# Will this change to a Trainium2 kernel pass its check?

The kernel runs 3 model parts in a row (bertb, ebf, cerebras) on the 8 cores of one Trainium2 chip. It is written with Tile and Bass and kept as a source tree under src/, which a build step joins into one file. The check builds it, runs it in the instruction-level simulator with the race detector on, and compares the outputs with a reference. The source before the change passes.

## The change

~~~diff
--- a/src/bertb/attend.py
+++ b/src/bertb/attend.py
@@ -19,7 +19,7 @@
         nc.tensor.wait_ge(att["mx"], j - 1)
     for b in range(2):
         key = 640 * half + 320 * b
-        op = nc.tensor.matmul(banks[:, b, 0:320], k.t[f"q{head}"][0:64, q : q + m], k.t[f"k{head}"][0:64, key : key + 320], start=True, stop=True)
+        op = nc.tensor.matmul(banks[:, b, 0:320], k.t[f"q{head}"][:, q : q + m], k.t[f"k{head}"][:, key : key + 320], start=True, stop=True)
     op.then_inc(att["sc"], 1)
     nc.vector.wait_ge(att["sc"], j + 1)
     nc.vector.tensor_reduce(k.t["pm"][0:m, j % 8 : j % 8 + 1], banks[:, :, 0:320], AX.XY, ALU.max).then_inc(att["mx"], 1)
@@ -109,7 +109,8 @@
     nc, s = k.nc, k.s
     nc.tensor.wait_ge(s.act, n.act)
     nc.tensor.wait_ge(s.dve, n.dve)
-    nc.tensor.wait_ge(s.pool, n.pool)
+    nc.tensor.wait_ge(s.pool, 12)
+    nc.scalar.preload_act_table_set("natural_log_exp_and_others")
     nc.scalar.wait_ge(s.pe, n.pe)
     nc.vector.wait_ge(s.pe, n.pe)
     nc.vector.memset(k.t["mixa"][:, T:], 0.0)
--- a/src/bertb/ffn.py
+++ b/src/bertb/ffn.py
@@ -12,6 +12,7 @@
     nc, s, t = k.nc, k.s, k.t
     wo = [k.u[f"bertb_wo{h}"] for h in range(2)]
     nc.tensor.wait_ge(s.first["own"], 64)
+    nc.tensor.wait_ge(s.first["rows0"], 32)
     nc.tensor.wait_ge(s.att["mx"], 2 * 16)
     for i in ORDER:
         m = TILES[i][1]
--- a/src/bertb/load.py
+++ b/src/bertb/load.py
@@ -1,23 +1,23 @@
 from concourse import bass
 from src.bertb.config import D, SEG0, SEGS, WIN
 from src.bertb.plan import B_DOWN, B_O
-from src.common import vec
-def rows_act(k):
+def first_act(k):
     nc, s, rows = k.nc, k.s, k.t["rows0"]
+    for i, name in enumerate(("bertb_w_q", "bertb_w_k", "bertb_w_v")):
+        nc.scalar.dma_start(out=k.t["wraw"][:, i], in_=k.ins[name][:, :].rearrange("(k p) n -> p k n", p=128)).then_inc(s.first["wqkv"], 16)
     for i, name in enumerate(("bertb_b_q", "bertb_b_k", "bertb_b_v")):
         nc.scalar.dma_start(out=rows[0:1, 192 * i : 192 * i + 192], in_=bass.AP(k.ins[name], 0, [[192, 1], [1, 192]])).then_inc(s.first["row"], 16)
-    for col, name in ((B_O, "bertb_b_o"), (B_DOWN, "bertb_b_down")):
-        nc.scalar.dma_start(out=rows[0:1, col : col + D], in_=bass.AP(k.ins[name], 0, [[D, 1], [1, D]])).then_inc(s.first["row"], 16)
-    vec.load(nc, s, k.ins, k.t["vec_rows"])
-    for i, name in enumerate(("bertb_g_m", "bertb_b_m")):
-        nc.scalar.dma_start(out=k.t["gm_bm"][:, i, :], in_=bass.AP(k.ins[name], 0, [[0, 120], [1, D]])).then_inc(s.first["bcast"], 16)
 def first_sync(k):
-    nc, s, x = k.nc, k.s, k.ins["bertb_x"]
-    for i, name in enumerate(("bertb_w_q", "bertb_w_k", "bertb_w_v")):
-        nc.sync.dma_start(out=k.t["wraw"][:, i], in_=k.ins[name][:, :].rearrange("(k p) n -> p k n", p=128)).then_inc(s.first["wqkv"], 16)
-    tiles = x[:, :].rearrange("(t p) d -> p t d", p=128)
+    nc, s = k.nc, k.s
+    tiles = k.ins["bertb_x"][:, :].rearrange("(t p) d -> p t d", p=128)
     for i in range(5):
         nc.sync.dma_start(out=k.t["xs"][:, 2 * i : 2 * i + 2, :], in_=tiles[:, 2 * i : 2 * i + 2, :]).then_inc(s.first[f"x{i}"], 16)
+def rows_sync(k):
+    nc, s = k.nc, k.s
+    for col, name in ((B_O, "bertb_b_o"), (B_DOWN, "bertb_b_down")):
+        nc.sync.dma_start(out=k.t["rows0"][0:1, col : col + D], in_=bass.AP(k.ins[name], 0, [[D, 1], [1, D]])).then_inc(s.first["rows0"], 16)
+    for i, name in enumerate(("bertb_g_m", "bertb_b_m")):
+        nc.sync.dma_start(out=k.t["gm_bm"][:, i, :], in_=bass.AP(k.ins[name], 0, [[0, 120], [1, D]])).then_inc(s.first["bcast"], 16)
 def own_sync(k, pid):
     nc, s, x, own, pad = k.nc, k.s, k.ins["bertb_x"], k.t["own"], k.dram["xpad"]
     last = SEG0 + 256 * (SEGS - 1) - 4
--- a/src/bertb/output.py
+++ b/src/bertb/output.py
@@ -8,7 +8,4 @@
         for g in range(3):
             row = 512 + 256 * g + 32 * rank
             to_rank0(out[row : row + 32, :], y0[40 * g + 4 : 40 * g + 36, 1, :], "out0")
-        if rank == 0:
-            k.nc.gpsimd.wait_ge(k.s.rx["out0"], SENDS * sum(exchange.engines(r) for r in range(8)))
-        k.nc.gpsimd.wait_ge(k.s.tx, exchange.ARRIVED + SENDS * exchange.engines(rank))
 
--- a/src/bertb/plan.py
+++ b/src/bertb/plan.py
@@ -10,11 +10,11 @@
         ("xT", [128, 6, PAD], BF16, 15360),
         ("wraw", [128, 3, 6, 192], BF16, 30816),
         ("wab", [128, 3, 6, 128], BF16, 37728),
-        ("ka", [65, T], BF16, 42336),
-        ("kb", [65, T], BF16, 44896),
-        ("qa", [65, T], BF16, 47456),
+        ("ka", [128, T], BF16, 42336),
+        ("kb", [128, T], BF16, 44896),
+        ("qa", [128, T], BF16, 47456),
         ("qbn", [64, PAD], BF16, 50016),
-        ("qb", [65, 8 * HALF], BF16, 52608),
+        ("qb", [128, 8 * HALF], BF16, 52608),
         ("vab", [128, 10, 2, 128], BF16, 54080),
         ("recv", [128, 8, LOC], BF16, 59200),
         ("rows0", [1, 2496], BF16, 62144),
--- a/src/bertb/project.py
+++ b/src/bertb/project.py
@@ -3,27 +3,35 @@
 from src.bertb.plan import AB, RAW
 from src.common.types import ACT, ALU
 CHUNKS = ((0, 512), (512, 512), (1024, 256))
-SELECT = 16
+SELECT = 12
+def frames(k, n):
+    nc, s, t = k.nc, k.s, k.t
+    nc.gpsimd.wait_ge(s.pool, n.pool)
+    for name in ("qa", "ka", "kb", "qb"):
+        nc.gpsimd.memset(t[name][64:128, :], 0.0).then_inc(s.pool, 1)
+    nc.gpsimd.wait_ge(s.pool, n.pool + 4)
+    for head in range(2):
+        nc.gpsimd.memset(t["vab"][:, :, head, HEAD:], 1.0).then_inc(s.pool, 1)
+    nc.gpsimd.wait_ge(s.pool, n.pool + 6)
+    for name in ("ka", "kb"):
+        nc.gpsimd.memset(t[name][64:65, :], 1.0).then_inc(s.pool, 1)
+    return n._replace(pool=n.pool + 8)
 def select(k, n):
     nc, s, t = k.nc, k.s, k.t
     h, not_h = 0, 1
-    nc.vector.memset(t["ka"][64:65, :], 1.0).then_inc(s.dve, 1)
-    nc.vector.memset(t["kb"][64:65, :], 1.0).then_inc(s.dve, 1)
-    for head in range(2):
-        nc.vector.memset(t["vab"][:, :, head, HEAD:], 1.0).then_inc(s.dve, 1)
     raw = t["rows0"][0:1, RAW:AB].rearrange("p (i c) -> p i c", i=3)
     ab = t["rows0"][0:1, AB : AB + 384].rearrange("p (i c) -> p i c", i=3)
     par = t["par"]
     pairs = [(t["wab"][:, i], t["wraw"][:, i], 128) for i in range(3)] + [(ab, raw, 1)]
     nc.vector.wait_ge(s.dve, n.dve)
     nc.vector.wait_ge(s.first["wqkv"], 48)
-    nc.vector.wait_ge(s.first["row"], 80)
+    nc.vector.wait_ge(s.first["row"], 48)
     for out, src, p in pairs:
         nc.vector.tensor_scalar(out[:, :, 0:64], src[:, :, 0:64], par[0:p, not_h : not_h + 1], None, ALU.mult).then_inc(s.dve, 1)
     for out, src, p in pairs:
         nc.vector.tensor_copy(out[:, :, 64:128], src[:, :, 64:128]).then_inc(s.dve, 1)
     for i, (out, src, p) in enumerate(pairs):
-        nc.vector.wait_ge(s.dve, n.dve + 5 + i)
+        nc.vector.wait_ge(s.dve, n.dve + 1 + i)
         nc.vector.scalar_tensor_tensor(out[:, :, 0:64], src[:, :, 128:192], par[0:p, h : h + 1], out[:, :, 0:64], ALU.mult, ALU.add).then_inc(s.dve, 1)
     return n._replace(dve=n.dve + SELECT)
 def transposes(k, n, lo, hi):
@@ -47,7 +55,7 @@
 def groups_before(i):
     return i + 3 * (i // 4)
 def evacs(i):
-    return i // 2 + 1 + 3 * (i // 4)
+    return i // 2 + 1 + 3 * (i // 4) + (SELECT if i % 2 == 0 and i >= 4 else 0)
 def chunk(k, n, c):
     nc, s, t = k.nc, k.s, k.t
     lo, size = CHUNKS[c]
@@ -57,14 +65,14 @@
         g = 3 * c + j
         bank = 4 + g % 4
         pe = n.pe + done + g + 1
-        before = n._replace(act=n.act + done // 2 + g, dve=n.dve + done // 2 + g)
+        before = n._replace(act=n.act + done // 2 + g, dve=n.dve + SELECT + done // 2 + g)
         if j == 0:
             nc.tensor.wait_ge(s.act, before.act)
             nc.tensor.wait_ge(s.dve, before.dve)
         elif g >= 4:
             was = n.act + min(4 * ((g - 4) // 3) + 4, 10) // 2 + g - 3
             nc.tensor.wait_ge(s.act, was)
-            nc.tensor.wait_ge(s.dve, was - n.act + n.dve)
+            nc.tensor.wait_ge(s.dve, was - n.act + n.dve + SELECT)
         if j < 2:
             w = 1 - j
             ps = k.arena.bank(bank, 128, size)
@@ -94,11 +102,12 @@
             nc.scalar.copy(out[64:128], v[64:128]).then_inc(s.act, 1)
 def emit(k, n):
     k.nc.tensor.wait_ge(k.s.pool, 4)
-    k.nc.tensor.wait_ge(k.s.dve, n.dve)
     for c in range(3):
         transposes(k, n, 4 * c, min(4 * c + 4, 10))
+        if c == 0:
+            select(k, n._replace(dve=n.dve + 2))
         chunk(k, n, c)
-    return n._replace(pe=n.pe + 19, act=n.act + 14, dve=n.dve + 14)
+    return n._replace(pe=n.pe + 19, act=n.act + 14, dve=n.dve + 14 + SELECT)
 def half_of_b(k, n):
     nc, s, par = k.nc, k.s, k.t["par"]
     nc.vector.memset(k.t["qbn"][:, T:], 0.0).then_inc(s.dve, 1)
--- a/src/cerebras/output.py
+++ b/src/cerebras/output.py
@@ -1,13 +1,10 @@
 from src.cerebras.config import COLS
 from src.common import exchange
 SENDS = 2
-def send(k, n, sent):
+def send(k, n):
     k.nc.gpsimd.wait_ge(k.s.dve, n.dve)
     k.nc.gpsimd.wait_ge(k.s.act, n.act)
     for rank, to_rank0 in exchange.arms(k):
         for i in range(2):
             to_rank0(k.dram["y2"][128 * i : 128 * i + 128, COLS * rank : COLS * rank + COLS], k.t["y2"][:, i, :], "out2")
-        if rank == 0:
-            k.nc.gpsimd.wait_ge(k.s.rx["out2"], SENDS * sum(exchange.engines(r) for r in range(8)))
-        k.nc.gpsimd.wait_ge(k.s.tx, sent(rank) + SENDS * exchange.engines(rank))
 
--- a/src/cerebras/plan.py
+++ b/src/cerebras/plan.py
@@ -24,7 +24,7 @@
             ("qb_raw", [128, T], BF16, 12448),
             ("qb2", [128, 128], BF16, 12960),
             ("vc", [128, 2, T], BF16, 13216),
-            ("mask", [128, 3, T], BF16, 74048),
+            ("mask", [128, 3, T], BF16, 28320),
             ("prob2", [128, 3, T], BF16, 14240),
             ("prob2T", [128, 3, 2, 128], BF16, 15776),
             ("mix_own", [128, 384], BF16, 17312),
--- a/src/common/consts.py
+++ b/src/common/consts.py
@@ -17,8 +17,9 @@
             ("stat", [128, 32], F32, 3968),
         ],
     )
+def load_id(nc, s, t):
+    nc.sync.dma_start(out=t["pid"][:], in_=bass.AP(nc.partition_id_tensor, 0, [[0, 128], [1, 1]])).then_inc(s.first["pid"], 16)
 def emit(nc, s, n, t):
-    nc.sync.dma_start(out=t["pid"][:], in_=bass.AP(nc.partition_id_tensor, 0, [[0, 128], [1, 1]])).then_inc(s.first["pid"], 16)
     nc.vector.memset(t["vec_rows"][:], 0.0).then_inc(s.dve, 1)
     nc.vector.memset(t["ones"][:], 1.0).then_inc(s.dve, 1)
     nc.vector.memset(t["par"][:, 4:5], -0.5).then_inc(s.dve, 1)
--- a/src/common/exchange.py
+++ b/src/common/exchange.py
@@ -16,6 +16,13 @@
                 out_ap=out, in_ap=in_, remote_sem=k.s.rx[sem], local_sem=k.s.tx, pid=to.pnc, routing_id=to.rid, dma_engine_mask=mask
             )
         yield rank, send
+def finish(k, broadcasts, sends):
+    for arm in k.nc.gpsimd.switch_core_id(n=128):
+        rank = arm.logical % N_CORE
+        if rank == 0:
+            for sem, count in sends:
+                k.nc.gpsimd.wait_ge(k.s.rx[sem], count * sum(engines(r) for r in range(N_CORE)))
+        k.nc.gpsimd.wait_ge(k.s.tx, ARRIVED * broadcasts + engines(rank) * sum(count for _, count in sends))
 def engines(rank):
     return 16 if rank < 4 else 8
 
--- a/src/common/sems.py
+++ b/src/common/sems.py
@@ -12,7 +12,7 @@
     tx: object
 ATT = ("sc", "mx", "nm", "rw", "rc", "st", "ex", "av", "mv")
 RX = ("mix0", "key0", "key1", "val0", "val1", "hand", "mix2", "row2", "stat2", "sum2", "out0", "out1", "out2", "seg2")
-FIRST = ("pid", "wqkv", "x0", "x1", "x2", "x3", "x4", "vec", "row", "xpad", "own", "bcast", "pbpad", "row1", "row2", "vec2", "xs2", "ebf_bias0", "ebf_bias1")
+FIRST = ("pid", "wqkv", "x0", "x1", "x2", "x3", "x4", "vec", "row", "rows0", "xpad", "own", "bcast", "pbpad", "row1", "row2", "vec2", "xs2", "ebf_bias0", "ebf_bias1")
 def alloc(tc):
     new = tc.alloc_semaphore
     return Sems(
--- a/src/common/vec.py
+++ b/src/common/vec.py
@@ -16,11 +16,11 @@
         c += n
     raise KeyError(name)
 def load(nc, s, ins, rows):
-    nc.scalar.wait_ge(s.dve, 1)
+    nc.sync.wait_ge(s.dve, 1)
     for name, n in COLUMNS:
         if name and name not in BY_CORE:
             c = column(name)
-            nc.scalar.dma_start(out=rows[c % 128 : c % 128 + n, c // 128, :], in_=bass.AP(ins[name], 0, [[128, n], [1, 128]])).then_inc(
+            nc.sync.dma_start(out=rows[c % 128 : c % 128 + n, c // 128, :], in_=bass.AP(ins[name], 0, [[128, n], [1, 128]])).then_inc(
                 s.first["vec"], 16
             )
 def transpose(nc, s, n, arena, rows, ident, vec, bank):
--- a/src/ebf/gate.py
+++ b/src/ebf/gate.py
@@ -4,13 +4,13 @@
 from src.common.vec import column
 from src.ebf.config import CH, EPS, LOC
 ORDER = tuple(range(12, 24)) + tuple(range(12))
-SUM_AT, SQ_AT = 18, 24
+SUM_AT = 18
 def up(k, n):
     nc, s, t = k.nc, k.s, k.t
     bias = cols(t["vec"], column("ebf_b_in"), 24)
     for i, h in enumerate(ORDER):
         if i == SUM_AT:
-            sum_channels(k, n, t["uT"], 4, n.act + 12)
+            sum_channels(k, n)
             center(k, n)
         w = k.u[f"ebf_in{h // 6}"]
         if h % 6 == 0:
@@ -25,15 +25,12 @@
         nc.scalar.wait_ge(s.pe, n.pe + i + 1 + (i >= SUM_AT))
         dst = t["uT"][:, h - 12, :] if h >= 12 else t["aT"][:, h, :]
         nc.scalar.activation(out=dst, in_=ps, func=ACT.Gelu_apprx_tanh, bias=bias[h]).then_inc(s.act, 1)
-    nc.tensor.wait_ge(s.dve, n.dve + 3)
-    sum_channels(k, n, t["sq"], 5, 0)
     scale(k, n)
-    return n._replace(pe=n.pe + 26, act=n.act + 24, dve=n.dve + 19, pool=n.pool + 1)
-def sum_channels(k, n, x, bank, act):
-    if act:
-        k.nc.tensor.wait_ge(k.s.act, act)
+    return n._replace(pe=n.pe + 27, act=n.act + 24, dve=n.dve + 20, pool=n.pool + 1)
+def sum_channels(k, n):
+    k.nc.tensor.wait_ge(k.s.act, n.act + 12)
     ones = k.t["ones"][:, 0:128]
-    accumulate(k.nc, k.arena.bank(bank, 128, LOC), [(ones, x[:, c, :]) for c in range(12)]).then_inc(k.s.pe, 1)
+    accumulate(k.nc, k.arena.bank(4, 128, LOC), [(ones, k.t["uT"][:, c, :]) for c in range(12)]).then_inc(k.s.pe, 1)
 def everywhere(stat):
     return stat.unsqueeze(1).broadcast_to([128, 12, LOC])
 def center(k, n):
@@ -46,17 +43,25 @@
     nc.vector.tensor_tensor(t["sq"][:], t["cT"][:], t["cT"][:], ALU.mult).then_inc(s.dve, 1)
 def scale(k, n):
     nc, s, t = k.nc, k.s, k.t
+    nc.tensor.wait_ge(s.dve, n.dve + 3)
+    var = k.arena.bank(5, LOC, 1)
+    accumulate(nc, var, [(t["sq"][:, c, :], t["ones"][:, 0:1]) for c in range(12)]).then_inc(s.pe, 1)
     nc.vector.wait_ge(s.pe, n.pe + 26)
-    nc.vector.tensor_scalar(t["mean_g"][:], k.arena.bank(5, 128, LOC), 1.0 / CH, EPS, ALU.mult, ALU.add).then_inc(s.dve, 1)
+    nc.vector.tensor_scalar(t["var_g"][:, 0:1], var, 1.0 / CH, EPS, ALU.mult, ALU.add).then_inc(s.dve, 1)
     nc.gpsimd.wait_ge(s.dve, n.dve + 4)
-    nc.gpsimd.tensor_tensor(t["rstd_g"][:], t["mean_g"][:], t["par"][:, 4:5].broadcast_to([128, LOC]), ALU.pow).then_inc(s.pool, 1)
+    nc.gpsimd.tensor_tensor(t["var_g"][:, 1:2], t["var_g"][:, 0:1], t["par"][0:LOC, 4:5], ALU.pow).then_inc(s.pool, 1)
     nc.vector.wait_ge(s.pool, n.pool + 1)
-    nc.vector.tensor_tensor(t["cT"][:], t["cT"][:], everywhere(t["rstd_g"][:]), ALU.mult).then_inc(s.dve, 1)
+    nc.vector.tensor_scalar(t["diag_g"][:], t["ident"][0:LOC, 0:LOC], t["var_g"][:, 1:2], None, ALU.mult).then_inc(s.dve, 1)
+    nc.tensor.wait_ge(s.dve, n.dve + 5)
+    rstd = k.arena.bank(4, 128, LOC)
+    accumulate(nc, rstd, [(t["ones_f"][0:LOC, :], t["diag_g"][:])]).then_inc(s.pe, 1)
+    nc.vector.wait_ge(s.pe, n.pe + 27)
+    nc.vector.tensor_tensor(t["cT"][:], t["cT"][:], everywhere(rstd), ALU.mult).then_inc(s.dve, 1)
     gain, bias = cols(t["vec"], column("ebf_g_s"), 12), cols(t["vec"], column("ebf_b_s"), 12)
-    nc.vector.wait_ge(s.dve, n.dve + 5)
+    nc.vector.wait_ge(s.dve, n.dve + 6)
     for c in range(12):
         nc.vector.tensor_scalar(t["uT"][:, c, :], t["cT"][:, c, :], gain[c], bias[c], ALU.mult, ALU.add).then_inc(s.dve, 1)
-    nc.vector.wait_ge(s.dve, n.dve + 17)
+    nc.vector.wait_ge(s.dve, n.dve + 18)
     for side, edge in ((2, slice(0, 4)), (3, slice(LOC - 4, LOC))):
         nc.vector.tensor_scalar(t["uT"][:, :, edge], t["uT"][:, :, edge], t["par"][:, side : side + 1], None, ALU.mult).then_inc(s.dve, 1)
 
--- a/src/ebf/output.py
+++ b/src/ebf/output.py
@@ -1,13 +1,10 @@
 from src.common import exchange
 SENDS = 3
-def send(k, n, sent):
+def send(k, n):
     k.nc.gpsimd.wait_ge(k.s.dve, n.dve)
     k.nc.gpsimd.wait_ge(k.s.act, n.act)
     for rank, to_rank0 in exchange.arms(k):
         for g in range(3):
             row = 256 * g + 32 * rank
             to_rank0(k.dram["y1"][row : row + 32, :], k.t["y1"][32 * g : 32 * g + 32, :], "out1")
-        if rank == 0:
-            k.nc.gpsimd.wait_ge(k.s.rx["out1"], SENDS * sum(exchange.engines(r) for r in range(8)))
-        k.nc.gpsimd.wait_ge(k.s.tx, sent(rank) + SENDS * exchange.engines(rank))
 
--- a/src/ebf/plan.py
+++ b/src/ebf/plan.py
@@ -9,7 +9,7 @@
 PE_VALUES = PE_KEYS + 6
 PE_QUERIES = PE_VALUES + 2
 PE_GATE = PE_QUERIES + 6
-PE_CONV = PE_GATE + 26
+PE_CONV = PE_GATE + 27
 PE_GATE_OUT = PE_CONV + 3
 PE_ATTEND = PE_GATE_OUT + 6
 PE_PROJECT = PE_ATTEND + 2
@@ -34,10 +34,12 @@
             ("cT", [128, 12, LOC], BF16, 15392),
             ("sq", [128, 12, LOC], BF16, 18272),
             ("mean_g", [128, LOC], F32, 21152),
-            ("rstd_g", [128, LOC], F32, 21632),
+            ("var_g", [LOC, 2], F32, 21632),
+            ("diag_g", [LOC, LOC], F32, 27840),
             ("gated", [128, 12, MID], BF16, 22112),
             ("pairT", [128, 12, MID], BF16, 24576),
-            ("mT", [128, 12, OWN], BF16, 27040),
+            ("mT", [128, 12, OWN], BF16, 15392),
+            ("ones_f", [128, 128], F32, 27328),
             ("prob", [128, 2, D], BF16, 29344),
             ("probT", [128, 2, 6, 128], BF16, 32416),
             ("key_all", [128, 8, 6, OWN], BF16, 35648),
@@ -48,15 +50,15 @@
             ("key_own", [128, 6, OWN], BF16, 58496),
             ("value_own", [OWN, D], BF16, 59648),
             ("qT", [128, 6, LOC], BF16, 61184),
-            ("x2", [OWN, D], BF16, 62624),
-            ("xhat2", [OWN, D], BF16, 64160),
-            ("h2T", [128, 6, OWN], BF16, 65696),
-            ("hid1T", [128, 12, OWN], BF16, 66848),
-            ("y1", [OWN, D], BF16, 69152),
-            ("hand_all", [128, 8, 6, 32], BF16, 70688),
-            ("max_sum", [LOC, 24], F32, 73760),
-            ("sel", [LOC, OWN], BF16, 73856),
-            ("ha_own", [128, 6, OWN], BF16, 66848),
+            ("x2", [OWN, D], BF16, 62720),
+            ("xhat2", [OWN, D], BF16, 64256),
+            ("h2T", [128, 6, OWN], BF16, 65792),
+            ("hid1T", [128, 12, OWN], BF16, 66944),
+            ("y1", [OWN, D], BF16, 61184),
+            ("hand_all", [128, 8, 6, 32], BF16, 69248),
+            ("max_sum", [LOC, 24], F32, 27232),
+            ("sel", [LOC, OWN], BF16, 27040),
+            ("ha_own", [128, 6, OWN], BF16, 66944),
             ("xhat3", [32, D], BF16, 54080),
             ("hand_own", [128, 6, 32], BF16, 58496),
         ],
--- a/src/ebf/taps.py
+++ b/src/ebf/taps.py
@@ -12,8 +12,9 @@
     diagonals(k, "dg3", column("ebf_merge_taps"), 3)
     return n._replace(pool=n.pool + 13)
 def select(k, n):
+    k.nc.gpsimd.memset(k.t["ones_f"][:], 1.0).then_inc(k.s.pool, 1)
     k.nc.gpsimd.tensor_copy(k.t["sel"][:].rearrange("p (g q) -> p g q", g=3), own(k.t["ident"][0:LOC, 0:LOC])).then_inc(k.s.pool, 1)
-    return n._replace(pool=n.pool + 1)
+    return n._replace(pool=n.pool + 2)
 def diagonals(k, out, first, taps):
     t, shape = k.t, [128, taps, 128]
     for c in range(12):
--- a/src/schedule.py
+++ b/src/schedule.py
@@ -36,20 +36,22 @@
 def bertb(k, pid):
     nc, s, t = k.nc, k.s, k.t
     n = Counts()
+    consts.load_id(nc, s, t)
+    load.first_act(k)
     load.first_sync(k)
     n = consts.emit(nc, s, n, t)
-    load.rows_act(k)
+    load.rows_sync(k)
     load.own_sync(k, pid)
-    nc.sync.wait_ge(s.dve, 1)
+    vec.load(nc, s, k.ins, t["vec_rows"])
     cer_load.columns(k, pid)
     ebf_load.position_bias(k)
     stream.load(nc, s, [u for u in k.u.values() if u.after <= bertb_plan.PE_OUT])
-    n = project.select(k, n)
+    n = project.frames(k, n)
     n = project.emit(k, n)
     n = project.half_of_b(k, n)
+    n = attend.emit(k, n)
     n = vec.transpose(nc, s, n, k.arena, t["vec_rows"], t["ident"], t["vec"], 0)
     n = taps.gate(k, n)
-    n = attend.emit(k, n)
     n = attend.windows_of_a(k, n)
     nc.gpsimd.wait_ge(s.att["mv"], len(attend.CHUNKS))
     nc.gpsimd.wait_ge(s.pool, n.pool)
@@ -64,14 +66,14 @@
     ffn.up(k, n)
     n = ffn.down(k, before_up)
     n = ffn.norm_m(k, n)
-    output.send(k, n)
+    n = taps.select(k, n)
     return n
 def ebf(k, n, pid):
     n = norm_in.emit(k, n)
-    n = taps.select(k, n)
     n = ebf_project.keys(k, n)
     n = ebf_project.values(k, n)
     ebf_project.send(k, n)
+    output.send(k, n)
     n = ebf_project.queries(k, n)
     n = gate.up(k, n)
     n = conv.taps(k, n)
@@ -86,11 +88,11 @@
     before_up = n
     mlp.up(k, n)
     n = mlp.down(k, before_up)
-    sent = lambda rank: exchange.ARRIVED * 5 + output.SENDS * exchange.engines(rank)
-    ebf_output.send(k, n, sent)
+    n = hand.emit(k, n)
+    ebf_output.send(k, n)
+    return n
+def cerebras(k, n, pid):
     n = cer_load.masks(k, n)
-    return hand.emit(k, n)
-def cerebras(k, n, pid):
     cer_load.residual(k, pid)
     n = cer_project.gains(k, n)
     n = cer_project.emit(k, n)
@@ -100,8 +102,8 @@
     n = cer_mlp.up(k, n)
     n = cer_mlp.down(k, n)
     n = cer_mlp.total(k, n)
-    sent = lambda rank: exchange.ARRIVED * 11 + (output.SENDS + ebf_output.SENDS) * exchange.engines(rank)
-    cer_output.send(k, n, sent)
+    cer_output.send(k, n)
+    exchange.finish(k, 11, (("out0", output.SENDS), ("out1", ebf_output.SENDS), ("out2", cer_output.SENDS)))
 def store(tc, outs, dram):
     nc = tc.nc
     with tc.If(nc.partition_id() == 0):
~~~

## Review

No result has been printed yet. The change moves tiles in the ebf and cerebras plans, gives four tiles of the bertb plan 128 partitions, reorders engines in bertb, and recounts semaphores. In which order do the bertb phases run on the unchanged source?

~~~text
$ cat -n src/schedule.py | sed -n '1,80p'
1	from contextlib import ExitStack
2	from src.bertb import attend, ffn, load, output, project
3	from src.bertb import plan as bertb_plan
4	from src.cerebras import attend as cer_attend
5	from src.cerebras import load as cer_load
6	from src.cerebras import mlp as cer_mlp
7	from src.cerebras import out as cer_out
8	from src.cerebras import output as cer_output
9	from src.cerebras import plan as cer_plan
10	from src.cerebras import project as cer_project
11	from src.common import arena as A
12	from src.common import consts, exchange, sems, stream, vec
13	from src.common.kernel import Kernel
14	from src.common.types import BF16, Counts
15	from src.ebf import attend as ebf_attend
16	from src.ebf import conv, gate, hand, merge, mlp, norm_in, taps
17	from src.ebf import load as ebf_load
18	from src.ebf import output as ebf_output
19	from src.ebf import plan as ebf_plan
20	from src.ebf import project as ebf_project
21	def run(tc, ins, outs):
22	    nc = tc.nc
23	    with ExitStack() as stack:
24	        arena = A.Arena(nc, stack)
25	        t = consts.tensors(arena) | bertb_plan.tensors(arena) | ebf_plan.tensors(arena) | cer_plan.tensors(arena)
26	        shapes = {"y0": [1280, 768], "y1": [768, 768], "y2": [256, 1536], "y1_all": [256, 768], "xpad": [264, 768], "pbpad": [12, ebf_plan.PB]}
27	        dram = {name: nc.dram_tensor(f"{name}_rows", shape, BF16) for name, shape in shapes.items()}
28	        pid = nc.sync.partition_id()
29	        units = stream.place(arena, bertb_plan.units(ins) + ebf_plan.units(ins, dram["pbpad"], pid) + cer_plan.units(ins, pid))
30	        k = Kernel(nc, sems.alloc(tc), t, units, arena, ins, dram)
31	        with tc.tile_critical(name="stack", no_gpsimd_drain=True):
32	            n = bertb(k, pid)
33	            n = ebf(k, n, pid)
34	            cerebras(k, n, pid)
35	        store(tc, outs, dram)
36	def bertb(k, pid):
37	    nc, s, t = k.nc, k.s, k.t
38	    n = Counts()
39	    load.first_sync(k)
40	    n = consts.emit(nc, s, n, t)
41	    load.rows_act(k)
42	    load.own_sync(k, pid)
43	    nc.sync.wait_ge(s.dve, 1)
44	    cer_load.columns(k, pid)
45	    ebf_load.position_bias(k)
46	    stream.load(nc, s, [u for u in k.u.values() if u.after <= bertb_plan.PE_OUT])
47	    n = project.select(k, n)
48	    n = project.emit(k, n)
49	    n = project.half_of_b(k, n)
50	    n = vec.transpose(nc, s, n, k.arena, t["vec_rows"], t["ident"], t["vec"], 0)
51	    n = taps.gate(k, n)
52	    n = attend.emit(k, n)
53	    n = attend.windows_of_a(k, n)
54	    nc.gpsimd.wait_ge(s.att["mv"], len(attend.CHUNKS))
55	    nc.gpsimd.wait_ge(s.pool, n.pool)
56	    exchange.scatter(k, t["recv"][:], t["send"][:].rearrange("p r q -> p (r q)"), "mix0", "R p (S f) -> S p R f")
57	    n = taps.merge(k, n)
58	    n = ffn.project(k, n)
59	    nc.sync.wait_ge(s.pe, n.pe)
60	    ebf_load.rows(k)
61	    stream.load(nc, s, [u for u in k.u.values() if bertb_plan.PE_OUT < u.after <= ebf_plan.PE_CONV])
62	    n = ffn.norm_a(k, n)
63	    before_up = n
64	    ffn.up(k, n)
65	    n = ffn.down(k, before_up)
66	    n = ffn.norm_m(k, n)
67	    output.send(k, n)
68	    return n
69	def ebf(k, n, pid):
70	    n = norm_in.emit(k, n)
71	    n = taps.select(k, n)
72	    n = ebf_project.keys(k, n)
73	    n = ebf_project.values(k, n)
74	    ebf_project.send(k, n)
75	    n = ebf_project.queries(k, n)
76	    n = gate.up(k, n)
77	    n = conv.taps(k, n)
78	    k.nc.sync.wait_ge(k.s.dve, n.dve)
79	    cer_load.rows(k, pid)
80	    stream.load(k.nc, k.s, [u for u in k.u.values() if u.after > ebf_plan.PE_CONV])
~~~

Open hazards: the moved transposes of vec, zero rows under q and k, the DVE recount. In attend.py, what orders the first scores pass, the row that is written to partition 64, and the banks?

~~~text
$ cat -n src/bertb/attend.py | sed -n '1,78p'
1	from src.bertb.config import SEG0, T
2	from src.bertb.project import windows
3	from src.common.types import ACT, ALU, AX
4	CHUNKS = (("a", 0, 256), ("a", 256, 512), ("a", 768, 512), ("b", 256, 480), ("b", 0, 256))
5	N_KEY = T // 128
6	N_UNIT = sum(-(-q // 128) for _, _, q in CHUNKS)
7	RING = 4
8	def units(c):
9	    _, q0, nq = CHUNKS[c]
10	    return [(q0 + u, min(128, nq - u)) for u in range(0, nq, 128)]
11	def unit0(c):
12	    return sum(len(units(i)) for i in range(c))
13	def score(k, c, u, half):
14	    nc, att = k.nc, k.s.att
15	    head, (q, m) = CHUNKS[c][0], units(c)[u]
16	    j = 2 * (unit0(c) + u) + half
17	    banks = k.arena.bank(2 * (j % 2), m, 1024).rearrange("p (b x) -> p b x", b=2)
18	    if j >= 2:
19	        nc.tensor.wait_ge(att["mx"], j - 1)
20	    for b in range(2):
21	        key = 640 * half + 320 * b
22	        op = nc.tensor.matmul(banks[:, b, 0:320], k.t[f"q{head}"][0:64, q : q + m], k.t[f"k{head}"][0:64, key : key + 320], start=True, stop=True)
23	    op.then_inc(att["sc"], 1)
24	    nc.vector.wait_ge(att["sc"], j + 1)
25	    nc.vector.tensor_reduce(k.t["pm"][0:m, j % 8 : j % 8 + 1], banks[:, :, 0:320], AX.XY, ALU.max).then_inc(att["mx"], 1)
26	def negate(k, c, u):
27	    nc, att = k.nc, k.s.att
28	    m, g = units(c)[u][1], unit0(c) + u
29	    nc.vector.wait_ge(att["mx"], 2 * g + 2)
30	    if g >= 4:
31	        nc.vector.wait_ge(att["rw"], g - 3)
32	    nc.vector.tensor_reduce(k.t["nm"][0:m, g % 4 : g % 4 + 1], k.t["pm"][0:m, 2 * g % 8 : 2 * g % 8 + 2], AX.X, ALU.max, negate=True).then_inc(att["nm"], 1)
33	def turn(k, c, u):
34	    nc, att = k.nc, k.s.att
35	    m, g = units(c)[u][1], unit0(c) + u
36	    nc.tensor.wait_ge(att["nm"], g + 1)
37	    if u == 0:
38	        nc.tensor.wait_ge(att["rc"], c)
39	    row = k.arena.bank(6, 1, m, 128 * u, row0=64)
40	    nc.tensor.matmul(row, k.t["nm"][0:m, g % 4 : g % 4 + 1], k.t["ident"][0:m, 0:m], start=True, stop=True).then_inc(att["rw"], 1)
41	def row_copy(k, c):
42	    head, q0, nq = CHUNKS[c]
43	    k.nc.scalar.wait_ge(k.s.att["rw"], unit0(c + 1))
44	    k.nc.scalar.copy(k.t[f"q{head}"][64:65, q0 : q0 + nq], k.arena.bank(6, 1, nq, row0=64)).then_inc(k.s.att["rc"], 1)
45	def turned(k, c, i):
46	    nc, att = k.nc, k.s.att
47	    head, q0, nq = CHUNKS[c]
48	    e = N_KEY * c + i
49	    if i == 0:
50	        nc.tensor.wait_ge(att["rc"], c + 1)
51	    if e >= 2:
52	        nc.tensor.wait_ge(att["ex"], e - 1)
53	    nc.tensor.matmul(
54	        k.arena.bank(4 + e % 2, 128, nq), k.t[f"k{head}"][:, 128 * i : 128 * i + 128], k.t[f"q{head}"][:, q0 : q0 + nq], start=True, stop=True
55	    ).then_inc(att["st"], 1)
56	def exponential(k, c, i):
57	    nc, att = k.nc, k.s.att
58	    nq, e = CHUNKS[c][2], N_KEY * c + i
59	    nc.scalar.wait_ge(att["st"], e + 1)
60	    if e >= RING:
61	        nc.scalar.wait_ge(att["av"], e - RING + 1)
62	    nc.scalar.activation(out=k.t["pt"][:, e % RING, 0:nq], in_=k.arena.bank(4 + e % 2, 128, nq), func=ACT.Exp).then_inc(att["ex"], 1)
63	def product(k, c, i):
64	    nc, att = k.nc, k.s.att
65	    head, _, nq = CHUNKS[c]
66	    e = N_KEY * c + i
67	    nc.tensor.wait_ge(att["ex"], e + 1)
68	    if i == 0:
69	        nc.tensor.wait_ge(att["mv"], c)
70	    nc.tensor.matmul(
71	        k.arena.bank(7, 128, nq), k.t["vab"][:, i, "ab".index(head), :], k.t["pt"][:, e % RING, 0:nq], start=i == 0, stop=i == N_KEY - 1
72	    ).then_inc(att["av"], 1)
73	def inverse(k, n, c):
74	    nc, s, att, t = k.nc, k.s, k.s.att, k.t
75	    nq = CHUNKS[c][2]
76	    nc.scalar.wait_ge(att["av"], N_KEY * (c + 1))
77	    if c:
78	        nc.scalar.wait_ge(att["mv"], c)
~~~

Lines 11 to 44 show that row_copy of a chunk follows all its turn matmuls through att rw, and that score precedes turn through att mx and nm, so partition 64 of q is still zero in the columns that a chunk scores if the fill is ordered. What does the rest of attend.py count, above all at the pool wait?

~~~text
$ cat -n src/bertb/attend.py | sed -n '76,147p'
76	    nc.scalar.wait_ge(att["av"], N_KEY * (c + 1))
77	    if c:
78	        nc.scalar.wait_ge(att["mv"], c)
79	    nc.scalar.activation(out=t["rinv"][:, 0:nq], in_=k.arena.bank(7, 64, nq, row0=64), func=ACT.Ln).then_inc(s.act, 1)
80	    nc.scalar.wait_ge(s.act, n.act + 2 * c + 1)
81	    nc.scalar.activation(out=t["rinv"][:, 0:nq], in_=t["rinv"][:, 0:nq], func=ACT.Exp, scale=-1.0).then_inc(s.act, 1)
82	def mix(k, n, c):
83	    nc, s, att, t = k.nc, k.s, k.s.att, k.t
84	    head, q0, nq = CHUNKS[c]
85	    num, rinv = k.arena.bank(7, 64, nq), t["rinv"][:, 0:nq]
86	    nc.vector.wait_ge(s.act, n.act + 2 * c + 2)
87	    if head == "a":
88	        nc.vector.tensor_tensor(t["mixa"][:, q0 : q0 + nq], num, rinv, ALU.mult).then_inc(att["mv"], 1)
89	        return
90	    dve = n.dve + 2 * (c - 3)
91	    for half in range(2):
92	        nc.vector.tensor_scalar(t["kept"][:, half, 0:nq], rinv, t["par"][0:64, 1 - half : 2 - half], None, ALU.mult).then_inc(s.dve, 1)
93	    for half in range(2):
94	        nc.vector.wait_ge(s.dve, dve + 1 + half)
95	        out = t["send"][64:128]
96	        if q0 == 0:
97	            out, by = out[:, :, 32 * half : 32 * half + 32], lambda ap: ap.rearrange("p (r q) -> p r q", r=8)
98	        else:
99	            out = out[:, :, 64:].rearrange("p r (g q) -> p g r q", g=3)[:, :, :, 20 * half : 20 * half + 20]
100	            by = lambda ap: ap.rearrange("p (g r q) -> p g r q", g=3, r=8)
101	        op = nc.vector.tensor_tensor(out, by(num), by(t["kept"][:, half, 0:nq]), ALU.mult)
102	    op.then_inc(att["mv"], 1)
103	def items(c):
104	    out = [(score, c, u, half) for u in range(len(units(c))) for half in range(2)]
105	    for u in range(len(units(c))):
106	        out.insert(min(len(out), 2 * u + 4 + u), (turn, c, u))
107	    return out
108	def emit(k, n):
109	    nc, s = k.nc, k.s
110	    nc.tensor.wait_ge(s.act, n.act)
111	    nc.tensor.wait_ge(s.dve, n.dve)
112	    nc.tensor.wait_ge(s.pool, n.pool)
113	    nc.scalar.wait_ge(s.pe, n.pe)
114	    nc.vector.wait_ge(s.pe, n.pe)
115	    nc.vector.memset(k.t["mixa"][:, T:], 0.0)
116	    def run(item):
117	        f, c, u = item[0], item[1], item[2]
118	        f(k, *item[1:])
119	        if f is score and item[3] == 1:
120	            negate(k, c, u)
121	    for item in items(0):
122	        run(item)
123	    row_copy(k, 0)
124	    for c in range(len(CHUNKS)):
125	        ahead = items(c + 1) if c + 1 < len(CHUNKS) else []
126	        turned(k, c, 0)
127	        turned(k, c, 1)
128	        for i in range(N_KEY):
129	            exponential(k, c, i)
130	            for item in ahead[len(ahead) * i // 9 : len(ahead) * (i + 1) // 9] if i < 9 else []:
131	                run(item)
132	            product(k, c, i)
133	            if i + 2 < N_KEY:
134	                turned(k, c, i + 2)
135	            if i == N_KEY - 2 and ahead:
136	                row_copy(k, c + 1)
137	        inverse(k, n, c)
138	        mix(k, n, c)
139	    return n._replace(act=n.act + 2 * len(CHUNKS), dve=n.dve + 4)
140	def windows_of_a(k, n):
141	    nc, s, t = k.nc, k.s, k.t
142	    nc.gpsimd.wait_ge(s.att["mv"], 3)
143	    send = t["send"][0:64]
144	    nc.gpsimd.tensor_copy(send[:, :, 0:64], t["mixa"][:, 0:SEG0].rearrange("p (r q) -> p r q", r=8)).then_inc(s.pool, 1)
145	    segs = windows(t["mixa"], SEG0 - 4, 40).rearrange("p (g r) q -> p g r q", g=3)
146	    nc.gpsimd.tensor_copy(send[:, :, 64:].rearrange("p r (g q) -> p g r q", g=3), segs).then_inc(s.pool, 1)
147	    return n._replace(pool=n.pool + 2)
~~~

attend.py lines 108 to 139 show ten ACT and four DVE increments in emit, and no s.pe increment from there. In project.py the change recounts DVE and moves the fills to gpsimd. Which engine writes which rows of ka, kb and vab there, and under which waits?

~~~text
$ cat -n src/bertb/project.py | sed -n '1,80p'
1	from concourse import bass
2	from src.bertb.config import HEAD, SEG0, T
3	from src.bertb.plan import AB, RAW
4	from src.common.types import ACT, ALU
5	CHUNKS = ((0, 512), (512, 512), (1024, 256))
6	SELECT = 16
7	def select(k, n):
8	    nc, s, t = k.nc, k.s, k.t
9	    h, not_h = 0, 1
10	    nc.vector.memset(t["ka"][64:65, :], 1.0).then_inc(s.dve, 1)
11	    nc.vector.memset(t["kb"][64:65, :], 1.0).then_inc(s.dve, 1)
12	    for head in range(2):
13	        nc.vector.memset(t["vab"][:, :, head, HEAD:], 1.0).then_inc(s.dve, 1)
14	    raw = t["rows0"][0:1, RAW:AB].rearrange("p (i c) -> p i c", i=3)
15	    ab = t["rows0"][0:1, AB : AB + 384].rearrange("p (i c) -> p i c", i=3)
16	    par = t["par"]
17	    pairs = [(t["wab"][:, i], t["wraw"][:, i], 128) for i in range(3)] + [(ab, raw, 1)]
18	    nc.vector.wait_ge(s.dve, n.dve)
19	    nc.vector.wait_ge(s.first["wqkv"], 48)
20	    nc.vector.wait_ge(s.first["row"], 80)
21	    for out, src, p in pairs:
22	        nc.vector.tensor_scalar(out[:, :, 0:64], src[:, :, 0:64], par[0:p, not_h : not_h + 1], None, ALU.mult).then_inc(s.dve, 1)
23	    for out, src, p in pairs:
24	        nc.vector.tensor_copy(out[:, :, 64:128], src[:, :, 64:128]).then_inc(s.dve, 1)
25	    for i, (out, src, p) in enumerate(pairs):
26	        nc.vector.wait_ge(s.dve, n.dve + 5 + i)
27	        nc.vector.scalar_tensor_tensor(out[:, :, 0:64], src[:, :, 128:192], par[0:p, h : h + 1], out[:, :, 0:64], ALU.mult, ALU.add).then_inc(s.dve, 1)
28	    return n._replace(dve=n.dve + SELECT)
29	def transposes(k, n, lo, hi):
30	    nc, s, t = k.nc, k.s, k.t
31	    for i in range(lo, hi):
32	        bank = i % 4
33	        nc.tensor.wait_ge(s.first[f"x{i // 2}"], 16)
34	        if i >= 4:
35	            nc.tensor.wait_ge(s.act if i % 2 else s.dve, (n.act if i % 2 else n.dve) + evacs(i - 4))
36	        for c in range(6):
37	            op = nc.tensor.transpose(k.arena.bank16(bank, 128, 128, 128 * c), t["xs"][:, i, 128 * c : 128 * c + 128], t["ident"][:])
38	        op.then_inc(s.pe, 1)
39	        src = k.arena.bank16(bank, 128, 768).rearrange("p (c q) -> p c q", c=6)
40	        dst = t["xT"][:, :, 128 * i : 128 * i + 128]
41	        if i % 2:
42	            nc.scalar.wait_ge(s.pe, n.pe + groups_before(i) + 1)
43	            nc.scalar.copy(dst, src).then_inc(s.act, 1)
44	        else:
45	            nc.vector.wait_ge(s.pe, n.pe + groups_before(i) + 1)
46	            nc.vector.tensor_copy(dst, src).then_inc(s.dve, 1)
47	def groups_before(i):
48	    return i + 3 * (i // 4)
49	def evacs(i):
50	    return i // 2 + 1 + 3 * (i // 4)
51	def chunk(k, n, c):
52	    nc, s, t = k.nc, k.s, k.t
53	    lo, size = CHUNKS[c]
54	    tiles = size // 128
55	    done = min(4 * c + 4, 10)
56	    for j in range(3):
57	        g = 3 * c + j
58	        bank = 4 + g % 4
59	        pe = n.pe + done + g + 1
60	        before = n._replace(act=n.act + done // 2 + g, dve=n.dve + done // 2 + g)
61	        if j == 0:
62	            nc.tensor.wait_ge(s.act, before.act)
63	            nc.tensor.wait_ge(s.dve, before.dve)
64	        elif g >= 4:
65	            was = n.act + min(4 * ((g - 4) // 3) + 4, 10) // 2 + g - 3
66	            nc.tensor.wait_ge(s.act, was)
67	            nc.tensor.wait_ge(s.dve, was - n.act + n.dve)
68	        if j < 2:
69	            w = 1 - j
70	            ps = k.arena.bank(bank, 128, size)
71	            for c6 in range(6):
72	                nc.tensor.matmul(ps, t["wab"][:, w, c6, :], t["xT"][:, c6, lo : lo + size], start=c6 == 0, stop=False)
73	            nc.tensor.matmul(ps, t["rows0"][0:1, AB + 128 * w : AB + 128 * w + 128], t["ones"][0:1, 0:size], start=False, stop=True).then_inc(s.pe, 1)
74	        else:
75	            for i in range(tiles):
76	                ps = k.arena.bank(bank, 128, 128, 128 * i)
77	                for c6 in range(6):
78	                    nc.tensor.matmul(ps, t["xT"][:, c6, lo + 128 * i : lo + 128 * i + 128], t["wab"][:, 2, c6, :], start=c6 == 0, stop=False)
79	                op = nc.tensor.matmul(ps, t["ones"][0:1, 0:128], t["rows0"][0:1, AB + 256 : AB + 384], start=False, stop=True)
80	            op.then_inc(s.pe, 1)
~~~

Project lines 49 to 67 hold counts that the change alters. Which rows do the evacuations of the chunks and half_of_b write, and with how many increments for each engine?

~~~text
$ cat -n src/bertb/project.py | sed -n '80,121p'
80	            op.then_inc(s.pe, 1)
81	        nc.vector.wait_ge(s.pe, pe)
82	        nc.scalar.wait_ge(s.pe, pe)
83	        a, b = k.arena.bank(bank, 64, size), k.arena.bank(bank, 64, size, row0=64)
84	        if j == 0:
85	            nc.vector.tensor_copy(t["ka"][0:64, lo : lo + size], a).then_inc(s.dve, 1)
86	            nc.scalar.copy(t["kb"][0:64, lo : lo + size], b).then_inc(s.act, 1)
87	        elif j == 1:
88	            nc.vector.tensor_scalar(t["qa"][0:64, lo : lo + size], a, 0.125, None, ALU.mult).then_inc(s.dve, 1)
89	            nc.scalar.activation(out=t["qbn"][:, lo : lo + size], in_=b, func=ACT.Copy, scale=0.125).then_inc(s.act, 1)
90	        else:
91	            v = k.arena.bank(bank, 128, 128 * tiles).rearrange("p (i h c) -> p i h c", i=tiles, h=2)
92	            out = t["vab"][:, 4 * c : 4 * c + tiles, :, 0:HEAD]
93	            nc.vector.tensor_copy(out[0:64], v[0:64]).then_inc(s.dve, 1)
94	            nc.scalar.copy(out[64:128], v[64:128]).then_inc(s.act, 1)
95	def emit(k, n):
96	    k.nc.tensor.wait_ge(k.s.pool, 4)
97	    k.nc.tensor.wait_ge(k.s.dve, n.dve)
98	    for c in range(3):
99	        transposes(k, n, 4 * c, min(4 * c + 4, 10))
100	        chunk(k, n, c)
101	    return n._replace(pe=n.pe + 19, act=n.act + 14, dve=n.dve + 14)
102	def half_of_b(k, n):
103	    nc, s, par = k.nc, k.s, k.t["par"]
104	    nc.vector.memset(k.t["qbn"][:, T:], 0.0).then_inc(s.dve, 1)
105	    nc.vector.wait_ge(s.act, n.act)
106	    nc.vector.wait_ge(s.dve, n.dve + 1)
107	    out = k.t["qb"][0:64, :]
108	    tokens = k.t["qbn"][:, 0:SEG0].rearrange("p (r q) -> p r q", r=8)
109	    parts = (
110	        (out[:, 0:256].rearrange("p (r q) -> p r q", r=8), lambda half: tokens[:, :, 32 * half : 32 * half + 32]),
111	        (out[:, 256:].rearrange("p (w q) -> p w q", w=24), lambda half: windows(k.t["qbn"], SEG0 - 4 + 20 * half, 20)),
112	    )
113	    for dst, src in parts:
114	        nc.vector.tensor_scalar(dst, src(0), par[0:64, 1:2], None, ALU.mult).then_inc(s.dve, 1)
115	    for i, (dst, src) in enumerate(parts):
116	        nc.vector.wait_ge(s.dve, n.dve + 2 + i)
117	        nc.vector.scalar_tensor_tensor(dst, src(1), par[0:64, 0:1], dst, ALU.mult, ALU.add).then_inc(s.dve, 1)
118	    return n._replace(dve=n.dve + 5)
119	def windows(tensor, first, width):
120	    rows, cols = tensor.shape
121	    return bass.AP(tensor, first, [[cols, rows], [32, 24], [1, width]])
~~~

The recount closes on project.py lines 29 to 101: with 12 increments of select after two evacuations, evacs and the chunk waits meet the intended increments, and rows 0 to 63 and 64 to 127 stay apart. PE no longer waits for DVE first. Which engine fills ident in consts.py, and with how many pool increments?

~~~text
$ cat -n src/common/consts.py | sed -n '1,42p'
1	from concourse import bass
2	from src.common import arena as A
3	from src.common.types import ALU, BF16, F32, U32
4	def tensors(arena):
5	    return A.table(
6	        arena, A.CONST, A.DIAG,
7	        [
8	            ("ident", [128, 128], BF16, 0),
9	            ("flip", [128, 120], BF16, 256),
10	            ("ones", [128, 512], BF16, 512),
11	            ("vec", [128, 384], F32, 1536),
12	            ("vec_rows", [128, 3, 128], BF16, 3072),
13	            ("par", [128, 8], F32, 3840),
14	            ("pid", [128, 1], U32, 3872),
15	            ("pid_f", [128, 1], F32, 3904),
16	            ("bit", [128, 1], U32, 3936),
17	            ("stat", [128, 32], F32, 3968),
18	        ],
19	    )
20	def emit(nc, s, n, t):
21	    nc.sync.dma_start(out=t["pid"][:], in_=bass.AP(nc.partition_id_tensor, 0, [[0, 128], [1, 1]])).then_inc(s.first["pid"], 16)
22	    nc.vector.memset(t["vec_rows"][:], 0.0).then_inc(s.dve, 1)
23	    nc.vector.memset(t["ones"][:], 1.0).then_inc(s.dve, 1)
24	    nc.vector.memset(t["par"][:, 4:5], -0.5).then_inc(s.dve, 1)
25	    nc.gpsimd.memset(t["ident"][:], 0.0).then_inc(s.pool, 1)
26	    nc.gpsimd.memset(t["flip"][:], 0.0).then_inc(s.pool, 1)
27	    nc.gpsimd.wait_ge(s.pool, n.pool + 2)
28	    for name, base, step, width in (("ident", 0, -1, 128), ("flip", -119, 1, 120)):
29	        nc.gpsimd.affine_select(
30	            out=t[name][:], in_=t[name][:], compare_op=ALU.not_equal, fill=1.0, base=base, pattern=[[step, width]], channel_multiplier=1
31	        ).then_inc(s.pool, 1)
32	    par, pid_f = t["par"], t["pid_f"]
33	    nc.vector.wait_ge(s.first["pid"], 16)
34	    nc.vector.tensor_copy(pid_f[:], t["pid"][:]).then_inc(s.dve, 1)
35	    nc.vector.tensor_scalar(t["bit"][:], t["pid"][:], 1, None, ALU.bitwise_and).then_inc(s.dve, 1)
36	    nc.vector.wait_ge(s.dve, n.dve + 5)
37	    nc.vector.tensor_scalar(par[:, 2:3], pid_f[:], 0.5, None, ALU.is_gt).then_inc(s.dve, 1)
38	    nc.vector.tensor_scalar(par[:, 3:4], pid_f[:], 6.5, None, ALU.is_lt).then_inc(s.dve, 1)
39	    nc.vector.tensor_copy(par[:, 0:1], t["bit"][:]).then_inc(s.dve, 1)
40	    nc.vector.wait_ge(s.dve, n.dve + 8)
41	    nc.vector.tensor_scalar(par[:, 1:2], par[:, 0:1], -1.0, 1.0, ALU.mult, ALU.add).then_inc(s.dve, 1)
42	    return n._replace(pool=n.pool + 4, dve=n.dve + 9)
~~~

The transpose of the vector columns now follows the attention. Which PSUM bank, which waits and which engine does vec.transpose use?

~~~text
$ cat -n src/common/vec.py | sed -n '1,33p'
1	from concourse import bass
2	COLUMNS = [
3	    ("bertb_b_up", 24), ("ebf_g_a", 6), ("ebf_b_a", 6), ("ebf_g_g", 6), ("ebf_b_g", 6), ("ebf_b_q", 6), ("ebf_b_k", 6),
4	    ("ebf_b_in", 24), ("ebf_b_o", 6), ("ebf_b_out", 6), ("bertb_g_a", 6), ("bertb_b_a", 6), ("ebf_g_m", 6), ("ebf_b_m", 6), (None, 8),
5	    ("ebf_g_s", 12), ("ebf_b_s", 12), ("ebf_taps", 84), ("ebf_b_mup", 12), (None, 8),
6	    ("ebf_merge_taps", 36), ("cerebras_g_a", 12), ("cerebras_b_a", 12), ("cerebras_g_m", 12), ("cerebras_b_m", 12),
7	    ("cerebras_b_q", 2), ("cerebras_b_k", 2), ("cerebras_b_up", 6), (None, 34),
8	]
9	BY_CORE = ("cerebras_b_q", "cerebras_b_k")
10	N_DMA = sum(name is not None for name, _ in COLUMNS) - len(BY_CORE)
11	def column(name):
12	    c = 0
13	    for other, n in COLUMNS:
14	        if other == name:
15	            return c
16	        c += n
17	    raise KeyError(name)
18	def load(nc, s, ins, rows):
19	    nc.scalar.wait_ge(s.dve, 1)
20	    for name, n in COLUMNS:
21	        if name and name not in BY_CORE:
22	            c = column(name)
23	            nc.scalar.dma_start(out=rows[c % 128 : c % 128 + n, c // 128, :], in_=bass.AP(ins[name], 0, [[128, n], [1, 128]])).then_inc(
24	                s.first["vec"], 16
25	            )
26	def transpose(nc, s, n, arena, rows, ident, vec, bank):
27	    nc.tensor.wait_ge(s.first["vec"], 16 * N_DMA)
28	    nc.tensor.wait_ge(s.first["vec2"], 64)
29	    for i in range(3):
30	        nc.tensor.transpose(arena.bank16(bank, 128, 128, 128 * i), rows[:, i, :], ident[:]).then_inc(s.pe, 1)
31	    nc.vector.wait_ge(s.pe, n.pe + 3)
32	    nc.vector.tensor_copy(vec[:], arena.bank16(bank, 128, 384)).then_inc(s.dve, 1)
33	    return n._replace(pe=n.pe + 3, dve=n.dve + 1)
~~~

In ffn.py the change adds a wait on rows0. Which lines read own, rows0 and the PSUM banks after attention, and what guards the bank that vec.transpose used?

~~~text
$ cat -n src/bertb/ffn.py | sed -n '1,70p'
1	from src.bertb.config import D, EPS, LOC, TILES
2	from src.bertb.plan import B_DOWN, B_O
3	from src.common import norm, stream, transpose
4	from src.common.types import ACT, ALU
5	from src.common.vec import column
6	ORDER = (1, 0)
7	def pair(k, bank, m):
8	    return k.arena.bank(bank, m, 1024).rearrange("p (b x) -> p b x", b=2)[:, :, 0:384]
9	def halves(ap):
10	    return ap.rearrange("p (b x) -> p b x", b=2)
11	def project(k, n):
12	    nc, s, t = k.nc, k.s, k.t
13	    wo = [k.u[f"bertb_wo{h}"] for h in range(2)]
14	    nc.tensor.wait_ge(s.first["own"], 64)
15	    nc.tensor.wait_ge(s.att["mx"], 2 * 16)
16	    for i in ORDER:
17	        m = TILES[i][1]
18	        for b in range(2):
19	            ps = pair(k, 2 * i, m)[:, b]
20	            nc.tensor.matmul(ps, t["ident"][0:m, 0:m], t["own"][0:m, i, 384 * b : 384 * b + 384], start=True, stop=False)
21	            nc.tensor.matmul(ps, t["ones"][0:1, 0:m], t["rows0"][0:1, B_O + 384 * b : B_O + 384 * b + 384], start=False, stop=False)
22	    for w in wo:
23	        stream.arrived(nc.tensor, s, w)
24	    nc.tensor.wait_ge(s.rx["mix0"], 16)
25	    for i in ORDER:
26	        first, m = TILES[i]
27	        for r in range(8):
28	            for b in range(2):
29	                op = nc.tensor.matmul(
30	                    pair(k, 2 * i, m)[:, b], t["recv"][:, r, first : first + m], wo[r % 2].tensor[:, r // 2, 384 * b : 384 * b + 384], start=False, stop=r == 7
31	                )
32	        op.then_inc(s.pe, 1)
33	    return n._replace(pe=n.pe + 2)
34	def norm_a(k, n):
35	    nc, s, t = k.nc, k.s, k.t
36	    gain = [t["vec"][:, column("bertb_g_a") + c : column("bertb_g_a") + c + 1] for c in range(6)]
37	    bias = [t["vec"][:, column("bertb_b_a") + c : column("bertb_b_a") + c + 1] for c in range(6)]
38	    for o, i in enumerate(ORDER):
39	        m = TILES[i][1]
40	        nc.vector.wait_ge(s.pe, n.pe - 1 + o)
41	        norm.stats(nc, s, n.dve + 3 * o, n.pool + 3 * o, pair(k, 2 * i, m), t["stat"], m, 16 * i, EPS, t["par"])
42	    for o, i in enumerate(ORDER):
43	        m = TILES[i][1]
44	        nc.scalar.wait_ge(s.pool, n.pool + 3 * o + 3)
45	        norm.normalize(nc, s, halves(t["zhat"][0:m, i, :]), pair(k, 2 * i, m), t["stat"], m, 16 * i)
46	    for o, i in enumerate(ORDER):
47	        first, m = TILES[i]
48	        outs = [t["x1T"][:, c, first : first + m] for c in range(6)]
49	        nc.tensor.wait_ge(s.act, n.act + o + 1)
50	        transpose.to_psum(nc, s, k.arena, t["zhat"][:, i, :], t["ident"], m, (4 + 2 * o, 5 + 2 * o))
51	        nc.vector.wait_ge(s.pe, n.pe + 2 * o + 1)
52	        transpose.out_dve(nc, s, k.arena, outs, gain, bias, m, 4 + 2 * o)
53	        nc.scalar.wait_ge(s.pe, n.pe + 2 * o + 2)
54	        transpose.out_act(nc, s, k.arena, outs, gain, bias, m, 5 + 2 * o)
55	    return n._replace(dve=n.dve + 12, pool=n.pool + 6, act=n.act + 8, pe=n.pe + 4)
56	def up(k, n):
57	    nc, s, t = k.nc, k.s, k.t
58	    nc.tensor.wait_ge(s.dve, n.dve)
59	    nc.tensor.wait_ge(s.act, n.act)
60	    for h in range(24):
61	        w = k.u[f"bertb_up{h // 6}"]
62	        if h % 6 == 0:
63	            stream.arrived(nc.tensor, s, w)
64	        if h >= 4:
65	            nc.tensor.wait_ge(s.act, n.act + h - 3)
66	        ps = k.arena.bank(h % 4, 128, LOC)
67	        for c in range(6):
68	            op = nc.tensor.matmul(ps, w.tensor[:, c, 128 * (h % 6) : 128 * (h % 6) + 128], t["x1T"][:, c, :], start=c == 0, stop=c == 5)
69	        op.then_inc(s.pe, 1)
70	        nc.scalar.wait_ge(s.pe, n.pe + h + 1)
~~~

ffn.py lines 12 to 21, with the wait on rows0 that the diff adds, show PE filling banks 0 and 1 for i=0 after waits on own, rows0 and att mx alone, while vec.py line 32 has DVE read bank 0 after attention. A new hazard opens: that read may lose its guard. Are bank and bank16 of arena.py the same memory?

~~~text
$ cat -n src/common/arena.py | sed -n '1,33p'
1	from src.common.types import BF16, F32, U8
2	BASE = 16512
3	SLOT = 9216
4	N_SLOT = 11
5	CONST = BASE + N_SLOT * SLOT
6	CONST_BYTES = 4096
7	DIAG = CONST + CONST_BYTES
8	DIAG_BYTES = 30720
9	WORK = DIAG + DIAG_BYTES
10	END = 229344
11	BANK = 512
12	class Arena:
13	    def __init__(self, nc, stack):
14	        self.nc = nc
15	        stack.enter_context(nc.sbuf_tensor("slab", [128, END - BASE], U8))
16	        self.psum = nc.alloc_psum_tensor("psum", [128, 8 * BANK], F32)
17	        self.psum16 = self.psum[:].bitcast(BF16)
18	    def place(self, name, shape, dtype, offset):
19	        assert BASE <= offset and offset % 32 == 0, (name, offset)
20	        return self.nc.alloc_sbuf_tensor_at(name, shape, dtype, offset=offset)
21	    def bank(self, b, rows, cols, lo=0, row0=0):
22	        return self.psum[row0 : row0 + rows, b * BANK + lo : b * BANK + lo + cols]
23	    def bank16(self, b, rows, cols, lo=0):
24	        return self.psum16[0:rows, 2 * b * BANK + lo : 2 * b * BANK + lo + cols]
25	def table(arena, base, limit, rows):
26	    out = {}
27	    for name, shape, dtype, offset in rows:
28	        size = 4 if dtype == F32 else 2
29	        for n in shape[1:]:
30	            size *= n
31	        assert base + offset + size <= limit, (name, base + offset + size, limit)
32	        out[name] = arena.place(name, shape, dtype, base + offset)
33	    return out
~~~

arena.py lines 16 to 24 answer that bank and bank16 are one PSUM tensor, so vec.transpose and ffn.project share bytes in bank 0. Which lines of the docs say what the race detector compares and which orders it accepts?

~~~text
$ grep -rnE '[Rr]ace detect|data race|happens.before|race_detect' docs
(library or docs, not printed)
~~~

The grep pointed to 02-psum.md lines 189 and 206: when two engines use the same 32-partition quadrant of one bank without an order, the simulator's race detector reports a conflict. The bank 0 hazard stays open until every wait of PE is known. For the PE chain of bertb, which waits stand in src/bertb, and does any line there make PE wait after vec.transpose for the DVE copy?

~~~text
$ grep -rnE 'tensor\.wait_ge|nc\.tensor, s' src/bertb
src/bertb/project.py:33:        nc.tensor.wait_ge(s.first[f"x{i // 2}"], 16)
src/bertb/project.py:35:            nc.tensor.wait_ge(s.act if i % 2 else s.dve, (n.act if i % 2 else n.dve) + evacs(i - 4))
src/bertb/project.py:62:            nc.tensor.wait_ge(s.act, before.act)
src/bertb/project.py:63:            nc.tensor.wait_ge(s.dve, before.dve)
src/bertb/project.py:66:            nc.tensor.wait_ge(s.act, was)
src/bertb/project.py:67:            nc.tensor.wait_ge(s.dve, was - n.act + n.dve)
src/bertb/project.py:96:    k.nc.tensor.wait_ge(k.s.pool, 4)
src/bertb/project.py:97:    k.nc.tensor.wait_ge(k.s.dve, n.dve)
src/bertb/ffn.py:14:    nc.tensor.wait_ge(s.first["own"], 64)
src/bertb/ffn.py:15:    nc.tensor.wait_ge(s.att["mx"], 2 * 16)
src/bertb/ffn.py:23:        stream.arrived(nc.tensor, s, w)
src/bertb/ffn.py:24:    nc.tensor.wait_ge(s.rx["mix0"], 16)
src/bertb/ffn.py:49:        nc.tensor.wait_ge(s.act, n.act + o + 1)
src/bertb/ffn.py:58:    nc.tensor.wait_ge(s.dve, n.dve)
src/bertb/ffn.py:59:    nc.tensor.wait_ge(s.act, n.act)
src/bertb/ffn.py:63:            stream.arrived(nc.tensor, s, w)
src/bertb/ffn.py:65:            nc.tensor.wait_ge(s.act, n.act + h - 3)
src/bertb/ffn.py:87:            stream.arrived(nc.tensor, s, w)
src/bertb/ffn.py:88:        nc.tensor.wait_ge(s.act, n.act + h + 1)
src/bertb/attend.py:19:        nc.tensor.wait_ge(att["mx"], j - 1)
src/bertb/attend.py:36:    nc.tensor.wait_ge(att["nm"], g + 1)
src/bertb/attend.py:38:        nc.tensor.wait_ge(att["rc"], c)
src/bertb/attend.py:50:        nc.tensor.wait_ge(att["rc"], c + 1)
src/bertb/attend.py:52:        nc.tensor.wait_ge(att["ex"], e - 1)
src/bertb/attend.py:67:    nc.tensor.wait_ge(att["ex"], e + 1)
src/bertb/attend.py:69:        nc.tensor.wait_ge(att["mv"], c)
src/bertb/attend.py:110:    nc.tensor.wait_ge(s.act, n.act)
src/bertb/attend.py:111:    nc.tensor.wait_ge(s.dve, n.dve)
src/bertb/attend.py:112:    nc.tensor.wait_ge(s.pool, n.pool)
~~~

In docs/trainium-docs/memories/02-psum.md, lines 185 to 212, does the page say that a PE write beside an unordered DVE read of one bank is reported, as the earlier grep suggested?

~~~text
$ cat -n docs/trainium-docs/memories/02-psum.md | sed -n '185,212p'
(library or docs, not printed)
~~~

docs/trainium-docs/memories/02-psum.md answers yes: the detector reports two engines that use the same 32-partition quadrant of one bank without an order. Does the check report a race on bank 0?

## Verdict

1. The change moves vec.transpose from before attend.emit to after it. PE writes PSUM bank 0 (vec.py line 30), and DVE copies it to vec (line 32).
2. Before, attend.py line 111 made PE wait for s.dve through that copy. Now that wait comes before the transposes.
3. The next PE work is ffn.project. Before its bank 0 fill for i=0 (ffn.py lines 16 to 21), PE waits for own, rows0 and att mx 32. The DVE copy increments none of these; the mix0 wait stands later, at line 24. bank and bank16 are one tensor (arena.py lines 16 to 24). The copy also stands behind the last mix on DVE, so PE likely overtakes it: a data race, the heaviest risk.
4. The DVE recount closes: SELECT is 12 after two evacuations, and evacs and the chunk waits match (project.py lines 29 to 101).
5. Partition 64 closes: row_copy follows the scores through rw (attend.py lines 33 to 44), and PE waits for pool 12, which is 4 plus 8.
6. The moved ebf tiles and the fp32 matmul of the gate were not followed to each reader and weigh less.

Forecast: data race.

## The check

~~~text
tile_stack_bertb_ebf_cerebras.py: 41 modules, 1854 lines
E   concourse.bass_interp.WorkerRaceCondition: Worker process crashed during simulation: 1 (exit code 1), 2 (exit code 1), 3 (exit code 1), 4 (exit code 1), 5 (exit code 1), 6 (exit code 1), 7 (exit code 1), 8 (exit code 1)
E   Worker 1 raised bass_rust.PsumBankConflict: PSUM bank conflict (core 0): DVE READ(psum) and the earlier PE WRITE(psum) both use PSUM bank 0, partitions 0-31, and nothing orders them: the earlier instruction is PE instruction #360 and engine DVE is only synchronized with PE instructions through #355. Two engines may not access one 2048-byte PSUM bank within the same 32-partition quadrant at the same time, reads included and whether or not their bytes overlap (here partitions 0-63 on PE and 0-127 on DVE): the bank is one single-ported RAM per partition and the hardware does not arbitrate. On trn2 the NEFF runs to completion and NRT reports TRAINIUM_NC_ERROR_TYPE_PSUM_COLLISION (NRT_EXEC_COMPLETED_WITH_ERR, code 1004), a colliding read can return corrupted data and a colliding Activation or DVE write is mostly dropped; measured for every pairing of a PE write, an Activation read or write and a DVE read or write in one block, clean across quadrants and across banks. Order the two with a semaphore wait, or put them on different banks. (neuron-cc's scheduler fences such pairs, in a pas
E   Prior Instruction I-1332 :  PE Matmult out=[dt.float32@psum_set:[[4096, 64], [1, 384]]] in=[dt.bfloat16@timed_kernel/own_116_set:[[1536, 64], [1, 384]], dt.bfloat16@timed_kernel/ident_94_set:[[128, 64], [1, 64]]] start_tensor_calc=True stop_tensor_calc=False tile_size=(64, 64) tile_position=(0, 0)  layer=timed_kernel
E   Current Instruction I-1291 : DVE TensorCopy wait:S[pe]>=22 out=[dt.float32@timed_kernel/vec_97_set:[[384, 128], [1, 384]]] in=[dt.bfloat16@psum_set:[[8192, 128], [1, 384]]]  update:S[dve]++1 layer=timed_kernel
E   Prior WRITE AP: PhysicalAccessPattern(ap=[[4096, 64], [1, 384]], offset=0, dtype=dt.float32, dynamic_ap_info=None, memref='psum', memsetref='psum_set', shape_register=None, bass_ap=None)
E   Current READ AP: PhysicalAccessPattern(ap=[[8192, 128], [1, 384]], offset=0, dtype=dt.bfloat16, dynamic_ap_info=None, memref='psum', memsetref='psum_set', shape_register=None, bass_ap=None)
E   Prior Instruction Traceback:
E     File "test_sim_stack_bertb_ebf_cerebras.py", line 1161, in test_tile_stack_bertb_ebf_cerebras
E       _rtest()
E     File "test_sim_stack_bertb_ebf_cerebras.py", line 867, in test_tile_stack_bertb_ebf_cerebras
E       _ret = tile_stack_bertb_ebf_cerebras_kernel(tc, ins, outs)
E     File "src/main.py:15, in tile_stack_bertb_ebf_cerebras_kernel
E       schedule__run(tc, ins, outs)
E     File "src/schedule.py:32, in schedule__run
E       n = schedule__bertb(k, pid)
E     File "src/schedule.py:60, in schedule__bertb
E       n = bertb_ffn__project(k, n)
E     File "src/bertb/ffn.py:21, in bertb_ffn__project
E       nc.tensor.matmul(ps, t["ident"][0:m, 0:m], t["own"][0:m, i, 384 * b : 384 * b + 384], start=True, stop=False)
E   Current Instruction Traceback:
E     File "test_sim_stack_bertb_ebf_cerebras.py", line 1161, in test_tile_stack_bertb_ebf_cerebras
E       _rtest()
E     File "test_sim_stack_bertb_ebf_cerebras.py", line 867, in test_tile_stack_bertb_ebf_cerebras
E       _ret = tile_stack_bertb_ebf_cerebras_kernel(tc, ins, outs)
E     File "src/main.py:15, in tile_stack_bertb_ebf_cerebras_kernel
E       schedule__run(tc, ins, outs)
E     File "src/schedule.py:32, in schedule__run
E       n = schedule__bertb(k, pid)
E     File "src/schedule.py:53, in schedule__bertb
E       n = common_vec__transpose(nc, s, n, k.arena, t["vec_rows"], t["ident"], t["vec"], 0)
E     File "src/common/vec.py:32, in common_vec__transpose
E       nc.vector.tensor_copy(vec[:], arena.bank16(bank, 128, 384)).then_inc(s.dve, 1)
E   (The other workers' errors are in this exception's `raised`, and on stderr.)
1 failed
~~~

## Finding the cause

The check reports PsumBankConflict on bank 0 between ffn.py line 21 and vec.py line 32. Bank 4 is a candidate: attend.py line 67 makes PE await all 50 exponentials. Its next user is norm_a. Does norm.py make that user follow the DVE copy?

~~~text
$ cat -n src/common/norm.py | sed -n '1,23p'
1	from src.common.types import ACT, ALU
2	MEAN, VAR, RSTD, SHIFT = 12, 13, 14, 15
3	REGION = 16
4	def stats(nc, s, dve, pool, x, stat, m, base, eps, par, shift=True):
5	    st = stat[0:m, base : base + 12].rearrange("p (a b) -> p a b", a=2)
6	    for i in range(2):
7	        nc.vector.bn_stats(out=st[:, i, :], in_=x[:, i, :]).then_inc(s.dve, 1)
8	    nc.vector.wait_ge(s.dve, dve + 2)
9	    nc.vector.bn_aggr(out=stat[0:m, base + MEAN : base + VAR + 1], in_=st).then_inc(s.dve, 1)
10	    rstd(nc, s, dve + 3, pool, stat, m, base, eps, par)
11	    if shift:
12	        col = lambda c: stat[0:m, base + c : base + c + 1]
13	        nc.gpsimd.wait_ge(s.pool, pool + 2)
14	        nc.gpsimd.tensor_scalar(col(SHIFT), col(MEAN), col(RSTD), -1.0, ALU.mult, ALU.mult).then_inc(s.pool, 1)
15	def rstd(nc, s, dve, pool, stat, m, base, eps, par):
16	    col = lambda c: stat[0:m, base + c : base + c + 1]
17	    nc.gpsimd.wait_ge(s.dve, dve)
18	    nc.gpsimd.tensor_scalar(col(VAR), col(VAR), eps, None, ALU.add).then_inc(s.pool, 1)
19	    nc.gpsimd.wait_ge(s.pool, pool + 1)
20	    nc.gpsimd.tensor_tensor(col(RSTD), col(VAR), par[0:m, 4:5], ALU.pow).then_inc(s.pool, 1)
21	def normalize(nc, s, out, x, stat, m, base):
22	    col = lambda c: stat[0:m, base + c : base + c + 1]
23	    nc.scalar.activation(out=out, in_=x, func=ACT.Identity, bias=col(SHIFT), scale=col(RSTD)).then_inc(s.act, 1)
~~~

norm.py lines 17 to 23 answer yes: gpsimd waits for DVE, ACT waits for gpsimd in norm_a, and PE waits for ACT at ffn.py line 49. Bank 4 thus needs no new wait. Does the check pass, or does a further fault appear once the transposes leave bank 0?

The message names PSUM bank 0: DVE reads it in vec.py line 32, and PE had written it in ffn.py line 21 with no order between the two. The change moved vec.transpose behind attend.emit, so the PE wait for s.dve at the head of attend.emit no longer covers the copy of vec. PE transposes into bank 0, then starts the own fill of ffn.project, waiting for own, rows0 and att mx, none of which the copy increments. On bank 4, PE has awaited all 50 exponentials through product, so the ACT reads are over. The next writer, the norm_a transposes, waits for ACT, which waits for gpsimd, which waits for DVE statistics issued after the copy. The own fill keeps its early start.

~~~diff
--- a/src/schedule.py
+++ b/src/schedule.py
@@ -50,7 +50,7 @@
     n = project.emit(k, n)
     n = project.half_of_b(k, n)
     n = attend.emit(k, n)
-    n = vec.transpose(nc, s, n, k.arena, t["vec_rows"], t["ident"], t["vec"], 0)
+    n = vec.transpose(nc, s, n, k.arena, t["vec_rows"], t["ident"], t["vec"], 4)
     n = taps.gate(k, n)
     n = attend.windows_of_a(k, n)
     nc.gpsimd.wait_ge(s.att["mv"], len(attend.CHUNKS))
~~~

The conflict on bank 0 should go away, and no conflict on bank 4 should take its place. The check likely passes; the risk that weighs most is a race on hand_own over key_own, whose order without the tx wait was left open.

~~~text
tile_stack_bertb_ebf_cerebras.py: 41 modules, 1854 lines
E   concourse.bass_interp.WorkerRaceCondition: Worker process crashed during simulation: 1 (exit code 1), 2 (exit code 1), 3 (exit code 1), 4 (exit code 1), 5 (exit code 1), 6 (exit code 1), 7 (exit code 1), 8 (exit code 1)
E   Worker 1 raised bass_rust.RaceCondition: Single-core race (core 0)
E   WRITE(timed_kernel/hand_own_166) without proper synchronization with prior op READ(timed_kernel/key_own_153) that updates tx to 32, but this WRITE only waited on tx >= 0. The prior op reads the source of core 0's remote-DMA group 1: 8 of 8 directions arrived; core 0 semaphore 143: arrival value 2, this WRITE is ordered after 16; core 4 semaphore 143: arrival value 16, this WRITE is ordered after 0; core 6 semaphore 143: arrival value 16, this WRITE is ordered after 0; core 7 semaphore 143: arrival value 16, this WRITE is ordered after 0; core 1 semaphore 143: arrival value 16, this WRITE is ordered after 0; core 2 semaphore 143: arrival value 16, this WRITE is ordered after 0; core 5 semaphore 143: arrival value 16, this WRITE is ordered after 0; core 3 semaphore 143: arrival value 16, this WRITE is ordered after 0 (semaphore values counted in increments since the start of the program).
E   Prior Instruction I-2003 :  PL RemoteDMABroadcastHostgenTriggerAnt wait:S[act]>=64 out=[dt.bfloat16@timed_kernel/key_all_148_set:[[4608, 128], [576, 8], [1, 288]]] in=[dt.bfloat16@timed_kernel/key_own_153_set:[[576, 128], [1, 288]]] contiguous_bytes=576 remote_sem=143 remote_sem_name=rx_key0 local_sem_update=SyncUpdate(sync_type='semaphore', id=156, ant_name='tx', update_mode='sem-add-imm', update_value=16, update_reg=None) src_stride_d=0 src_stride_i=262144 src_stride_j=0 dst_stride_s=1152 dst_stride_i=262144 dst_stride_j=0 dim_i=128 dim_j=1 dst_shared=False cce=0 cce_dtype=0 replica_group_size=8 port_peer_only=False  layer=timed_kernel
E   Current Instruction I-3932 : DVE TensorCopy wait:S[pe]>=139 out=[dt.bfloat16@timed_kernel/hand_own_166_set:[[192, 128], [1, 192]]] in=[dt.bfloat16@psum_set:[[8192, 128], [1, 192]]]  update:S[dve]++1 layer=timed_kernel
E   Prior READ AP: PhysicalAccessPattern(ap=[[576, 128], [1, 288]], offset=0, dtype=dt.bfloat16, dynamic_ap_info=None, memref='timed_kernel/key_own_153', memsetref='timed_kernel/key_own_153_set', shape_register=None, bass_ap=None)
E   Current WRITE AP: PhysicalAccessPattern(ap=[[192, 128], [1, 192]], offset=0, dtype=dt.bfloat16, dynamic_ap_info=None, memref='timed_kernel/hand_own_166', memsetref='timed_kernel/hand_own_166_set', shape_register=None, bass_ap=None)
E   Shadow view of prior READ:1157
E   Shadow view of current WRITE:2234
E   Prior Instruction Traceback:
E     File "test_sim_stack_bertb_ebf_cerebras.py", line 1161, in test_tile_stack_bertb_ebf_cerebras
E       _rtest()
E     File "test_sim_stack_bertb_ebf_cerebras.py", line 867, in test_tile_stack_bertb_ebf_cerebras
E       _ret = tile_stack_bertb_ebf_cerebras_kernel(tc, ins, outs)
E     File "src/main.py:15, in tile_stack_bertb_ebf_cerebras_kernel
E       schedule__run(tc, ins, outs)
E     File "src/schedule.py:33, in schedule__run
E       n = schedule__ebf(k, n, pid)
E     File "src/schedule.py:75, in schedule__ebf
E       ebf_project__send(k, n)
E     File "src/ebf/project.py:51, in ebf_project__send
E       common_exchange__gather(k, to, mine, f"key{i}", "R p f -> S p R f")
E     File "src/common/exchange.py:7, in common_exchange__gather
E       k.nc.gpsimd.remote_dma_broadcast_einops(out, in_, remote_sem=k.s.rx[sem], local_sem=k.s.tx, repeat=pattern, sizes=sizes or None)
E     File "concourse/bass.py", line 830, in remote_dma_broadcast_einops
E   Current Instruction Traceback:
E     File "test_sim_stack_bertb_ebf_cerebras.py", line 1161, in test_tile_stack_bertb_ebf_cerebras
E       _rtest()
E     File "test_sim_stack_bertb_ebf_cerebras.py", line 867, in test_tile_stack_bertb_ebf_cerebras
E       _ret = tile_stack_bertb_ebf_cerebras_kernel(tc, ins, outs)
E     File "src/main.py:15, in tile_stack_bertb_ebf_cerebras_kernel
E       schedule__run(tc, ins, outs)
E     File "src/schedule.py:33, in schedule__run
E       n = schedule__ebf(k, n, pid)
E     File "src/schedule.py:91, in schedule__ebf
E       n = ebf_hand__emit(k, n)
E     File "src/ebf/hand.py:20, in ebf_hand__emit
E       nc.vector.tensor_copy(t["hand_own"][:].rearrange("p c q -> p (c q)"), k.arena.bank16(0, 128, 6 * m)).then_inc(s.dve, 1)
E   caused by RuntimeError: in instruction I-3932: OpDebugInfo(OpDebugInfoData { op_name: None, tensorizer_id: None, filename: Some("tile_stack_bertb_ebf_cerebras.py"), lineno: Some(1451), bass_funcname: Some("ebf_hand__emit"), kernel_name: Some("test_tile_stack_bertb_ebf_cerebras:timed_kernel"), 
E   (The other workers' errors are in this exception's `raised`, and on stderr.)
1 failed
~~~

The output answers that bank 0 is cured and that hand_own over key_own now races, since no tx wait stands before hand.py line 20. Bytes 72320 to 73568 lie free in the new ebf plan. Which lines name gm_bm, pm, mixn, mixT1, xhat3, hand_own, send, key_own or value_own?

~~~text
$ grep -rnE '"(gm_bm|pm|mixn|mixT1|xhat3|hand_own|send|key_own|value_own)"' src
src/ebf/hand.py:14:    norm.normalize(nc, s, t["xhat3"][:], x, t["stat"], m, 0)
src/ebf/hand.py:17:        op = nc.tensor.transpose(k.arena.bank16(0, 128, m, m * c), t["xhat3"][:, 128 * c : 128 * c + 128], t["ident"][0:m, 0:m])
src/ebf/hand.py:20:    nc.vector.tensor_copy(t["hand_own"][:].rearrange("p c q -> p (c q)"), k.arena.bank16(0, 128, 6 * m)).then_inc(s.dve, 1)
src/ebf/hand.py:22:    exchange.gather(k, t["hand_all"][:].rearrange("p r c q -> p r (c q)"), t["hand_own"][:].rearrange("p c q -> p (c q)"), "hand", "R p f -> S p R f")
src/ebf/project.py:19:        dst = t["key_own"][:, m, :].rearrange("p (g q) -> p g q", g=3)
src/ebf/project.py:40:    nc.vector.tensor_copy(t["value_own"][:, 0:384], pair(k.arena, 4, OWN)[:, 0]).then_inc(s.dve, 1)
src/ebf/project.py:42:    nc.scalar.copy(t["value_own"][:, 384:], pair(k.arena, 4, OWN)[:, 1]).then_inc(s.act, 1)
src/ebf/project.py:50:        to, mine = t["key_all"][:, :, part].rearrange("p r m q -> p r (m q)"), t["key_own"][:, part].rearrange("p m q -> p (m q)")
src/ebf/project.py:56:        exchange.gather(k, t["value_all"][:, :, part], t["value_own"][:, part], f"val{i}", "R (g i) f -> S (R i) g f", g=6)
src/ebf/merge.py:13:        op = nc.tensor.transpose(k.arena.bank16(c // 3, 128, LOC, LOC * (c % 3)), t["mixn"][0:LOC, 128 * c : 128 * c + 128], t["ident"][0:LOC, 0:LOC])
src/ebf/merge.py:16:    flat = lambda b: t["mixT1"][:, 3 * b : 3 * b + 3, :].rearrange("p c q -> p (c q)")
src/ebf/merge.py:28:        accumulate(nc, ps, [(w.tensor[:, c, 128 * m : 128 * m + 128], near(t["mixT1"][:, c, :])) for c in range(6)]).then_inc(s.pe, 1)
src/ebf/plan.py:30:            ("mixn", [128, D], BF16, 4608),
src/ebf/plan.py:31:            ("mixT1", [128, 6, LOC], BF16, 6144),
src/ebf/plan.py:50:            ("key_own", [128, 6, OWN], BF16, 58496),
src/ebf/plan.py:51:            ("value_own", [OWN, D], BF16, 59648),
src/ebf/plan.py:62:            ("xhat3", [32, D], BF16, 54080),
src/ebf/plan.py:63:            ("hand_own", [128, 6, 32], BF16, 58496),
src/ebf/attend.py:81:    nc.vector.tensor_tensor(t["mixn"][0:LOC, :].rearrange("p (h e) -> p h e", h=HEADS), mix, sums.unsqueeze(2).broadcast_to([LOC, HEADS, HEAD]), ALU.mult).then_inc(s.dve, 1)
src/schedule.py:58:    exchange.scatter(k, t["recv"][:], t["send"][:].rearrange("p r q -> p (r q)"), "mix0", "R p (S f) -> S p R f")
src/bertb/plan.py:22:        ("gm_bm", [120, 2, D], BF16, 70208),
src/bertb/plan.py:23:        ("pm", [128, 8], F32, 73280),
src/bertb/plan.py:30:        ("send", [128, 8, LOC], BF16, 6688),
src/bertb/ffn.py:110:        nc.vector.scalar_tensor_tensor(halves(tmp), ps, col(norm.MEAN), halves(t["gm_bm"][0:m, 0, :]), ALU.subtract, ALU.mult).then_inc(s.dve, 1)
src/bertb/ffn.py:113:        nc.vector.scalar_tensor_tensor(t["y0"][0:m, i, :], tmp, col(norm.RSTD), t["gm_bm"][0:m, 1, :], ALU.mult, ALU.add).then_inc(s.dve, 1)
src/bertb/attend.py:25:    nc.vector.tensor_reduce(k.t["pm"][0:m, j % 8 : j % 8 + 1], banks[:, :, 0:320], AX.XY, ALU.max).then_inc(att["mx"], 1)
src/bertb/attend.py:32:    nc.vector.tensor_reduce(k.t["nm"][0:m, g % 4 : g % 4 + 1], k.t["pm"][0:m, 2 * g % 8 : 2 * g % 8 + 2], AX.X, ALU.max, negate=True).then_inc(att["nm"], 1)
src/bertb/attend.py:95:        out = t["send"][64:128]
src/bertb/attend.py:144:    send = t["send"][0:64]
src/bertb/load.py:20:        nc.sync.dma_start(out=k.t["gm_bm"][:, i, :], in_=bass.AP(k.ins[name], 0, [[0, 120], [1, D]])).then_inc(s.first["bcast"], 16)
~~~

In the plans the mixT1 tile, which ebf/merge.py fills from mixn, lies over send, the source of mix0. Does ebf/attend.py make the writer of mixn wait for keys from the other cores first?

~~~text
$ cat -n src/ebf/attend.py | sed -n '10,82p'
10	    bias = k.u[f"ebf_bias{h // 6}"]
11	    if h % 6 == 0:
12	        stream.arrived(nc.tensor, s, bias)
13	    if h >= 2:
14	        nc.tensor.wait_ge(att["ex"], ATT["ex"] + h - 1)
15	    ps = k.arena.bank(2 * (h % 2), LOC, 768)
16	    for g in range(3):
17	        window = bias.tensor[:, h % 6, 256 * g : 256 * g + 256].rearrange("p (r a i) -> p a r i", r=8, a=2)
18	        op = accumulate(nc, ps[:, 256 * g : 256 * g + 256], [(t["flip"][0:LOC, :], window)], start=g != 1, stop=False)
19	    if h % 6 == 5:
20	        op.then_inc(s.pe, 1)
21	    if h in (0, 6):
22	        nc.tensor.wait_ge(s.rx[f"key{h // 6}"], 16)
23	    for g in range(3):
24	        keys = rows_of(t["key_all"], h)[:, :, h // 2, 32 * g : 32 * g + 32].rearrange("p r (a i) -> p a r i", a=2)
25	        op = accumulate(nc, ps[:, 256 * g : 256 * g + 256], [(rows_of(t["qT"], h)[:, h // 2, :], keys)], start=False, stop=g != 0)
26	    op.then_inc(att["sc"], 1)
27	    nc.vector.wait_ge(att["sc"], ATT["sc"] + h + 1)
28	    nc.vector.tensor_reduce(t["max_sum"][:, h : h + 1], ps, AX.X, ALU.max, negate=True).then_inc(att["nm"], 1)
29	def exponential(k, n, h):
30	    nc, att, t = k.nc, k.s.att, k.t
31	    nc.scalar.wait_ge(att["nm"], ATT["nm"] + h + 1)
32	    if h >= 2:
33	        nc.scalar.wait_ge(att["st"], ATT["st"] + h - 1)
34	    nc.scalar.activation(
35	        out=t["prob"][0:LOC, h % 2, :], in_=k.arena.bank(2 * (h % 2), LOC, 768), func=ACT.Exp, bias=t["max_sum"][:, h : h + 1],
36	        accum_out=t["max_sum"][:, 12 + h : 13 + h],
37	    ).then_inc(att["ex"], 1)
38	def turn(k, n, h):
39	    nc, att, t = k.nc, k.s.att, k.t
40	    nc.tensor.wait_ge(att["ex"], ATT["ex"] + h + 1)
41	    if h >= 2:
42	        nc.tensor.wait_ge(att["mx"], ATT["mx"] + h - 1)
43	    for g in range(6):
44	        op = nc.tensor.transpose(k.arena.bank16(4 + h % 2, 128, 128, 128 * g), t["prob"][:, h % 2, 128 * g : 128 * g + 128], t["ident"][:])
45	    op.then_inc(att["st"], 1)
46	    nc.vector.wait_ge(att["st"], ATT["st"] + h + 1)
47	    if h >= 2:
48	        nc.vector.wait_ge(att["av"], ATT["av"] + h - 1)
49	    nc.vector.tensor_copy(t["probT"][:, h % 2].rearrange("p g q -> p (g q)"), k.arena.bank16(4 + h % 2, 128, 768)).then_inc(att["mx"], 1)
50	def product(k, n, h):
51	    nc, s, att, t = k.nc, k.s, k.s.att, k.t
52	    if h in (0, 6):
53	        nc.tensor.wait_ge(s.rx[f"val{h // 6}"], 16)
54	    nc.tensor.wait_ge(att["mx"], ATT["mx"] + h + 1)
55	    ps = k.arena.bank(6, 128, HEAD, HEAD * h)
56	    accumulate(nc, ps, [(t["probT"][:, h % 2, g, :], t["value_all"][:, g, HEAD * h : HEAD * h + HEAD]) for g in range(6)]).then_inc(att["av"], 1)
57	def emit(k, n):
58	    nc, s, att, t = k.nc, k.s, k.s.att, k.t
59	    nc.tensor.wait_ge(s.dve, n.dve)
60	    nc.tensor.wait_ge(s.act, n.act)
61	    nc.vector.memset(t["prob"][96:128], 0.0).then_inc(s.dve, 1)
62	    nc.scalar.wait_ge(s.dve, n.dve + 1)
63	    score(k, n, 0)
64	    score(k, n, 1)
65	    exponential(k, n, 0)
66	    for h in range(HEADS):
67	        if h + 1 < HEADS:
68	            exponential(k, n, h + 1)
69	        turn(k, n, h)
70	        if h + 2 < HEADS:
71	            score(k, n, h + 2)
72	        if h:
73	            product(k, n, h - 1)
74	    product(k, n, HEADS - 1)
75	    sums = t["max_sum"][:, 12:24]
76	    nc.vector.wait_ge(att["ex"], ATT["ex"] + HEADS)
77	    nc.vector.reciprocal(sums, sums).then_inc(s.dve, 1)
78	    nc.vector.wait_ge(s.dve, n.dve + 2)
79	    nc.vector.wait_ge(att["av"], ATT["av"] + HEADS)
80	    mix = k.arena.bank(6, LOC, 768).rearrange("p (h e) -> p h e", h=HEADS)
81	    nc.vector.tensor_tensor(t["mixn"][0:LOC, :].rearrange("p (h e) -> p h e", h=HEADS), mix, sums.unsqueeze(2).broadcast_to([LOC, HEADS, HEAD]), ALU.mult).then_inc(s.dve, 1)
82	    return n._replace(pe=n.pe + 2, dve=n.dve + 3)
~~~

In bertb/ffn.py, which engine reads gm_bm in norm_m, and with which counter, so that bytes 72320 on may be reused?

~~~text
$ cat -n src/bertb/ffn.py | sed -n '70,113p'
70	        op.then_inc(s.pe, 1)
71	        nc.scalar.wait_ge(s.pe, n.pe + h + 1)
72	        bias = t["vec"][:, column("bertb_b_up") + h : column("bertb_b_up") + h + 1]
73	        nc.scalar.activation(out=t["hidT"][:, h, :], in_=ps, func=ACT.Gelu_apprx_tanh, bias=bias).then_inc(s.act, 1)
74	    return n._replace(pe=n.pe + 24, act=n.act + 24)
75	def down(k, n):
76	    nc, s, t = k.nc, k.s, k.t
77	    for i in ORDER:
78	        first, m = TILES[i]
79	        for b in range(2):
80	            ps = pair(k, 4 + 2 * i, m)[:, b]
81	            nc.tensor.matmul(ps, t["ones"][0:1, 0:m], t["rows0"][0:1, B_DOWN + 384 * b : B_DOWN + 384 * b + 384], start=True, stop=False)
82	            for c in range(3):
83	                x1 = t["x1T"][:, 3 * b + c, first : first + m]
84	                nc.tensor.matmul(ps[:, 128 * c : 128 * c + 128], x1, t["ident"][:], start=False, stop=False)
85	    for h in range(24):
86	        w = k.u[f"bertb_down{h // 6}"]
87	        if h % 6 == 0:
88	            stream.arrived(nc.tensor, s, w)
89	        nc.tensor.wait_ge(s.act, n.act + h + 1)
90	        for i in ORDER:
91	            first, m = TILES[i]
92	            for b in range(2):
93	                op = nc.tensor.matmul(
94	                    pair(k, 4 + 2 * i, m)[:, b], t["hidT"][:, h, first : first + m], w.tensor[:, h % 6, 384 * b : 384 * b + 384], start=False, stop=h == 23
95	                )
96	            if h == 23 or (h % 6 == 5 and i == ORDER[1]):
97	                op.then_inc(s.pe, 1)
98	    return n._replace(pe=n.pe + 29, act=n.act + 24)
99	def norm_m(k, n):
100	    nc, s, t = k.nc, k.s, k.t
101	    nc.vector.wait_ge(s.first["bcast"], 32)
102	    for o, i in enumerate(ORDER):
103	        m = TILES[i][1]
104	        dve, pool = n.dve + 5 * o, n.pool + 2 * o
105	        col = lambda c: t["stat"][0:m, 16 * i + c : 16 * i + c + 1]
106	        ps, tmp = pair(k, 4 + 2 * i, m), t["tmp"][0:m, i, :]
107	        nc.vector.wait_ge(s.pe, n.pe - 1 + o)
108	        norm.stats(nc, s, dve, pool, ps, t["stat"], m, 16 * i, EPS, t["par"], shift=False)
109	        nc.vector.wait_ge(s.dve, dve + 3)
110	        nc.vector.scalar_tensor_tensor(halves(tmp), ps, col(norm.MEAN), halves(t["gm_bm"][0:m, 0, :]), ALU.subtract, ALU.mult).then_inc(s.dve, 1)
111	        nc.vector.wait_ge(s.dve, dve + 4)
112	        nc.vector.wait_ge(s.pool, pool + 2)
113	        nc.vector.scalar_tensor_tensor(t["y0"][0:m, i, :], tmp, col(norm.RSTD), t["gm_bm"][0:m, 1, :], ALU.mult, ALU.add).then_inc(s.dve, 1)
~~~

ffn.py lines 110 and 113 show DVE reading gm_bm, whose counts later ebf steps await; ebf/attend.py lines 22 and 53 make PE await keys and values before mixn. Does the check pass with hand_own on bytes of no other ebf tile, at 72320 to 72704?

The message names the DVE write of hand_own in hand.py line 20 against the key0 broadcast of project.py line 51, whose read of its source key_own is not ordered before that write. Both tiles start at 58496. That send raises tx to 32, but the write has waited on tx >= 0. The keys of the other cores in hand show that they sent, not that they received. Before, ebf_output.send stood ahead of hand.emit and made gpsimd wait on tx; the statistics of hand then carried that order over to DVE. The change moved hand.emit ahead and left the tx wait to exchange.finish. The new ebf plan leaves 72320 to 73568 free after hand_all, which ends at 69248 + 8 * 6 * 32 * 2 = 72320, so hand_own takes 384 bytes there.

~~~diff
--- a/src/ebf/plan.py
+++ b/src/ebf/plan.py
@@ -60,7 +60,7 @@
             ("sel", [LOC, OWN], BF16, 27040),
             ("ha_own", [128, 6, OWN], BF16, 66944),
             ("xhat3", [32, D], BF16, 54080),
-            ("hand_own", [128, 6, 32], BF16, 58496),
+            ("hand_own", [128, 6, 32], BF16, 72320),
         ],
     )
 def units(ins, pbpad, pid):
~~~

The race of hand_own with key_own should go away, and y0 and hand_all stay untouched by the new place. The check likely passes; the remaining risk is another reuse of a send source, such as mixT1 over send or y2 over value_own, that counted on the old tx waits.

~~~text
tile_stack_bertb_ebf_cerebras.py: 41 modules, 1854 lines
Relative error of output 0 in the simulator: 3.541e-03
Relative error of output 1 in the simulator: 5.658e-03
Relative error of output 2 in the simulator: 6.309e-03
1 passed
~~~

The fix was run again with one part left out at a time (lines of the changed kernel):
- src/ebf/plan.py:63: needed; without it: E   concourse.bass_interp.WorkerRaceCondition: Worker process crashed during simulation: 1 (exit code 1), 2 (exit code 1), 3 (exit code 1), 4 (exit code 1), 5 (exit code 1), 6 (exit code 1), 7 (exit c
- src/schedule.py:53: needed; without it: E   concourse.bass_interp.WorkerRaceCondition: Worker process crashed during simulation: 1 (exit code 1), 2 (exit code 1), 3 (exit code 1), 4 (exit code 1), 5 (exit code 1), 6 (exit code 1), 7 (exit c

## Why

The change moves vec.transpose behind attend.emit, so the PE wait for s.dve in attend.emit no longer covers the DVE copy out of PSUM bank 0 (vec.py line 32). PE fills that bank in ffn.py line 21, and the first run reports PsumBankConflict. With bank 4 the next run reports instead a RaceCondition: DVE writes hand_own over key_own, the source of the key0 broadcast, ordered only after tx >= 0. With hand_own at 72320 the check passes; leaving out either edit fails with WorkerRaceCondition.

The first try left hand_own on key_own, a risk its own forecast named: the change left the tx wait to exchange.finish, after hand.emit.

In these runs reuse of a bank or of a send's source failed where nothing ordered the two accesses, and held where waits ordered them or the tiles lay apart.

Read before the verdict: src/schedule.py:1-80, src/bertb/attend.py:1-78, src/bertb/attend.py:76-147, src/bertb/project.py:1-80, src/bertb/project.py:80-121, src/common/consts.py:1-42, src/common/vec.py:1-33, src/bertb/ffn.py:1-70, src/common/arena.py:1-33, docs/trainium-docs/memories/02-psum.md:185-212.
